# Will this change to a Trainium2 kernel pass its check?

The kernel runs 3 model parts in a row (unet, mamba780, pythia1b) on the 8 cores of one Trainium2 chip. It is written with Tile and Bass and kept as a source tree under src/, which a build step joins into one file. The check builds it, runs it in the instruction-level simulator with the race detector on, and compares the outputs with a reference. The source before the change passes.

## The change

~~~diff
--- a/src/common/project.py
+++ b/src/common/project.py
@@ -1,6 +1,6 @@
 from src.common.exchange import arrival
 ALL = range(10)
-def pieces(k, n, value, cut, width, products):
+def pieces(k, n, value, cut, width, products, aside=None):
     def part(product, chunks, a, b, first, last):
         bank, lhs, rhs, done = product
         for ch in chunks:
@@ -8,7 +8,9 @@
         if last and done is not None:
             mm.then_inc(done, 1)
     k.pe.wait_ge(arrival(k, n, "A"), value)
-    for p in products:
+    for i, p in enumerate(products):
+        if aside and aside[0] == i:
+            aside[1](k)
         part(p, range(8), 0, cut, True, False)
     k.pe.wait_ge(arrival(k, n, "F"), 2 * value)
     for p in products:
--- a/src/mamba/conv.py
+++ b/src/mamba/conv.py
@@ -1,8 +1,7 @@
 from src.common.kernel import ACT, ALU
 TAPS = (3, 4, 0, 1, 2)
 LEFT = 8
-PLACE = (1, 2, 0, 3, 4)
-READY = (2, 3, 1, 7, 8)
+READY = (5, 6, 4, 7, 8)
 def pad(k):
     k.dve.memset(k.sb["gT24"][:], 0.0)
     k.dve.memset(k.sb["uS"][:, :, 0:LEFT], 0.0).then_inc(k.sem("mc.dv"), 1)
@@ -13,7 +12,7 @@
     v.tensor_tensor(k.sb["uS"][:, x, LEFT : LEFT + 384], k.ps[1 + x][:, 0:384], k.sb["Rb"][:], ALU.mult).then_inc(k.sem("mc.dv"), 1)
 def taps(k, x):
     pe, s = k.pe, k.sb
-    pe.wait_ge(k.sem("mc.dv"), 2 + PLACE[x])
+    pe.wait_ge(k.sem("mc.dv"), 2 + x)
     for j in range(4):
         at = LEFT - 3 + j
         mm = pe.matmul(k.ps[1 + x][:, 0:384], s["dg"][:, 4 * TAPS[x] + j], s["uS"][:, x, at : at + 384], start=(j == 0), stop=(j == 3))
--- a/src/mamba/decay.py
+++ b/src/mamba/decay.py
@@ -5,8 +5,8 @@
     s, v, a, dv, ac = k.sb, k.dve, k.act, k.sem("md.dv"), k.sem("md.ac")
     a.wait_ge(k.sem("mp.dv"), 5)
     a.activation(s["na"][:], s["b18"][:, 6:12], ACT.Exp).then_inc(ac, 1)
-    v.wait_ge(k.sem("mj.pe"), 6)
-    v.wait_ge(k.sem("mn.pool"), 1)
+    v.wait_ge(k.sem("mj.pe"), 3)
+    v.wait_ge(k.sem("mn.ac"), 2)
     v.tensor_tensor(blocks(s["dx"][:]), blocks(bank[:, 0:18]), s["rst"][:].unsqueeze(2).to_broadcast([128, 3, 6]), ALU.mult).then_inc(dv, 1)
     v.wait_ge(dv, 1)
     v.tensor_tensor(blocks(s["dx"][:]), blocks(s["dx"][:]), s["b18"][:, 0:6].unsqueeze(1).to_broadcast([128, 3, 6]), ALU.add).then_inc(dv, 1)
@@ -39,13 +39,18 @@
     a.activation(s["er"][:], s["nrl"][:], ACT.Exp, scale=-1.0).then_inc(ac, 1)
     a.activation(s["de"][:], s["de"][:], ACT.Exp).then_inc(ac, 1)
     a.activation(s["et"][:], s["tot"][:], ACT.Exp).then_inc(ac, 1)
-def fades(k, g, bank):
+def factors(k):
+    s, v, dv = k.sb, k.dve, k.sem("md.dv")
+    v.wait_ge(k.sem("md.ac"), 7)
+    v.tensor_tensor(s["f2"][:], s["dt"][:, 0:12], s["de"][:, 0:12], ALU.mult).then_inc(dv, 1)
+    v.wait_ge(dv, 10)
+    v.tensor_tensor(s["f3"][:], s["f2"][:, 0:6], s["et"][:, 6:12], ALU.mult).then_inc(dv, 1)
+def fades(k, g, bank, sem, value):
     s, pe, a, fp, fa = k.sb, k.pe, k.act, k.sem("mf.pe"), k.sem("mf.ac")
     n = 4 if g < 4 else 2
     if g == 0:
-        pe.wait_ge(k.sem("md.dv"), 9)
-    elif g >= 2:
-        pe.wait_ge(fa, 4 * (g - 1))
+        pe.wait_ge(k.sem("md.dv"), 6)
+    pe.wait_ge(k.sem(sem), value)
     pe.matmul(bank[:, 0 : 128 * n], s["eye_bf"][:], s["mask4"][:, 0 : 128 * n], start=True, stop=False)
     for i in range(n):
         q = 4 * g + i
--- a/src/mamba/gate.py
+++ b/src/mamba/gate.py
@@ -1,20 +1,17 @@
 from src.common.kernel import ACT, ALU, BF
 from src.common.turn import columns, turn as turn_blocks
 from src.mamba.config import MINE
-def copy_z(k, c, bank):
+from src.mamba.ssd import CARRIED_DV, INSIDE
+def silu(k, c, bank):
     k.act.wait_ge(k.sem("mj.pe"), 11 - c)
-    k.act.wait_ge(k.sem("mn.pool"), 1)
-    k.act.activation(k.sb["sz"][:, c], bank[:, 0:MINE], ACT.Identity, scale=k.sb["rst"][:, c : c + 1]).then_inc(k.sem("mg.z"), 1)
-def silu(k, c):
-    k.act.wait_ge(k.sem("mg.z"), 3 - c)
-    k.act.activation(k.sb["sz"][:, c], k.sb["sz"][:, c], ACT.Silu).then_inc(k.sem("mg.ac"), 1)
+    k.act.activation(k.sb["sz"][:, c], bank[:, 0:MINE], ACT.Silu, scale=k.sb["rst"][:, c : c + 1]).then_inc(k.sem("mg.ac"), 1)
 def gate(k, c, bank):
     s, v, a = k.sb, k.dve, k.act
-    v.wait_ge(k.sem("ms.pe"), 10 - 2 * c)
+    v.wait_ge(k.sem("ms.pe"), INSIDE[c])
     v.wait_ge(k.sem("mg.ac"), 3 - c)
     y = bank[:, 0:MINE]
     if c:
-        v.wait_ge(k.sem("ms.dv"), 14 - c)
+        v.wait_ge(k.sem("ms.dv"), CARRIED_DV[c])
         v.tensor_tensor(s["ysum"][:, c - 1], y, s["ysum"][:, c - 1], ALU.add).then_inc(k.sem("mg.dv"), 1)
         v.wait_ge(k.sem("mg.dv"), 3 - c)
         y = s["ysum"][:, c - 1]
--- a/src/mamba/norm.py
+++ b/src/mamba/norm.py
@@ -1,9 +1,8 @@
 from src.common.exchange import arrival
 from src.common.kernel import ACT, ALU
-from src.common.roots import by_pool
 from src.mamba.config import CH, CHUNKS, EPS
 GATHER = 4
-SPLIT = (("mn.sqd", range(0, 6)), ("mn.sqa", range(6, 10)))
+SPLIT = (("mn.sqd", range(0, 7)), ("mn.sqa", range(7, 10)))
 def squares(k):
     y, sq = k.sb["yT"], k.sb["sq"]
     for eng in (k.dve, k.act):
@@ -23,11 +22,14 @@
     mm.then_inc(tp, 1)
     v.wait_ge(tp, 1)
     v.tensor_scalar(s["rst"][:], bank[:, 0:3], 1.0 / CH, EPS, ALU.mult, ALU.add).then_inc(dv, 1)
-    k.pool.wait_ge(dv, 1)
-    by_pool(k, s["rst"][:]).then_inc(k.sem("mn.pool"), 1)
+    a, ac, rst = k.act, k.sem("mn.ac"), s["rst"][:]
+    a.wait_ge(dv, 1)
+    a.activation(rst, rst, ACT.Ln).then_inc(ac, 1)
+    a.wait_ge(ac, 1)
+    a.activation(rst, rst, ACT.Exp, scale=-0.5).then_inc(ac, 1)
 def spread(k, bank):
     s, pe, tp = k.sb, k.pe, k.sem("mn.pe")
-    pe.wait_ge(k.sem("mn.pool"), 1)
+    pe.wait_ge(k.sem("mn.ac"), 2)
     for i in range(3):
         mm = pe.matmul(bank[:, 128 * i : 128 * i + 128], s["rst"][:, i : i + 1].to_broadcast([128, 128]), s["eye"][:])
     mm.then_inc(tp, 1)
--- a/src/mamba/plan.py
+++ b/src/mamba/plan.py
@@ -26,9 +26,10 @@
     ("gcol", (P, 17), F32), ("tapc", (P, 20), F32), ("b18", (P, 18), F32), ("skc", (P, 3), F32), ("rst", (P, 3), F32),
     ("dx", (P, 18), F32), ("dl", (P, 18), F32), ("dt", (P, 18), F32), ("da", (P, 18), F32), ("na", (P, 6), F32), ("nrl", (P, 18), F32),
     ("tot", (P, 18), F32), ("er", (P, 18), F32), ("de", (P, 18), F32), ("et", (P, 18), F32), ("ssq", (P, 3), F32),
-    ("rs", (96, 3), F32), ("rs24", (24, 1), F32), ("pickx", (P, 80), F32)])
+    ("rs", (96, 3), F32), ("rs24", (24, 1), F32), ("pickx", (P, 80), F32),
+    ("f2", (P, 12), F32), ("f3", (P, 6), F32)])
 PLAN += pack("UG", 12288, [("pb2", (P, CH), BF)])
-PLAN += pack("MA", 16992, [("rxs", (96, 3, 512), BF)])
+PLAN += pack("MA", 16992, [("rxs", (96, 3, 512), BF), ("vald3", (P, MINE), BF)])
 FIRST = UNET_LOADS
 L_U, L_UX, L_BC, L_BCX, L_Z, L_ZX, L_KP = range(FIRST, FIRST + 7)
 LOADS = FIRST + 7
--- a/src/mamba/proj.py
+++ b/src/mamba/proj.py
@@ -1,14 +1,16 @@
+from src.common.exchange import arrival
 from src.common.project import pieces, whole
 from src.mamba.config import BC, MINE, U
 from src.mamba.norm import GATHER
-def first(k, banks):
+def first(k, banks, aside):
     y, w = k.sb["yT"], k.sb["wub"]
     k.pe.wait_ge(k.sem("mp.w"), 14)
     pieces(k, GATHER, 48, 256, 384, [
-        (bank, lambda ch, at=at: w[:, ch, at : at + 128], lambda ch, a, b: y[:, ch, a:b], k.sem("mj.pe")) for bank, at in zip(banks, (U, BC, BC + 128))])
+        (bank, lambda ch, at=at: w[:, ch, at : at + 128], lambda ch, a, b: y[:, ch, a:b], k.sem("mj.pe")) for bank, at in zip(banks, (U, BC, BC + 128))], (2, aside))
 def dt(k, bank):
     y, w = k.sb["yT"], k.sb["wdt"]
-    k.pe.wait_ge(k.sem("un.y"), 4)
+    for piece, value in (("F", 96), ("B", 48)):
+        k.pe.wait_ge(arrival(k, GATHER, piece), value)
     k.pe.wait_ge(k.sem("mp.w"), 23)
     for i in range(3):
         whole(k, bank[:, 6 * i : 6 * i + 6], lambda ch: y[:, ch, 128 * i : 128 * i + 128], lambda ch: w[:, ch], k.sem("mj.pe"))
--- a/src/mamba/rows.py
+++ b/src/mamba/rows.py
@@ -3,7 +3,7 @@
 from src.common.roots import by_pool
 from src.mamba.config import CH, EPS, INNER, ROWS
 BLOCKS = (2, 1, 0)
-WHO = "ddadaaaaa"
+WHO = "ddaaaaaaa"
 def residual(k):
     s, p = k.sb, k.pool
     p.wait_ge(k.sem("un.y"), 4)
--- a/src/mamba/ssd.py
+++ b/src/mamba/ssd.py
@@ -1,5 +1,8 @@
 from src.common.kernel import ALU, BF
 from src.mamba.config import HEAD, HEADS, MINE
+INSIDE, CARRIED_PE, CARRIED_DV = {2: 5, 1: 8, 0: 9}, {2: 6, 1: 10}, {2: 11, 1: 13}
+FIRST_DV = {2: 6, 1: 8, 0: 10}
+STATE_DV, STATE_PE, COPIED_DV = {2: 5, 1: 7}, {2: 4, 1: 7}, {2: 9, 1: 12}
 def heads(ap):
     return ap.rearrange("p (h e) -> p h e", h=HEADS)
 def over(col, c, n):
@@ -14,8 +17,8 @@
     a.wait_ge(k.sem("ms.pe"), 1)
     a.copy(s["link"][:], bank[:, 0:384]).then_inc(k.sem("ms.ac"), 1)
     v.wait_ge(k.sem("ms.ac"), 1)
-    for c in range(3):
-        v.wait_ge(k.sem("mf.ac"), 6 * c + 6)
+    v.wait_ge(k.sem("mf.ac"), 18)
+    for c in (2, 1, 0):
         e = s["E"][:, 6 * c : 6 * c + 6]
         v.tensor_tensor(e, e, s["link"][:, 128 * c : 128 * c + 128].unsqueeze(1).to_broadcast([128, HEADS, 128]), ALU.mult).then_inc(k.sem("ms.dv"), 1)
 def turn(k):
@@ -31,35 +34,37 @@
     for c in range(2):
         mm = pe.transpose(b5[:, 512 + 128 * c : 640 + 128 * c], s["putT"][:, 128 * c : 128 * c + 128], eye[:])
     mm.then_inc(sp, 1)
+def turned(k, c):
+    b4, b5 = k.ps[4][:].bitcast(BF), k.ps[5][:].bitcast(BF)
+    return heads(b4[:, 512 * c : 512 * c + 384] if c < 2 else b5[:, 0:384])
 def values(k):
     s, v, a, sp, dv = k.sb, k.dve, k.act, k.sem("ms.pe"), k.sem("ms.dv")
-    b4, b5 = k.ps[4][:].bitcast(BF), k.ps[5][:].bitcast(BF)
     a.wait_ge(sp, 3)
-    a.copy(s["put2"][:].rearrange("p c n -> p (c n)"), b5[:, 512:768]).then_inc(k.sem("ms.ac"), 1)
+    a.copy(s["put2"][:].rearrange("p c n -> p (c n)"), k.ps[5][:].bitcast(BF)[:, 512:768]).then_inc(k.sem("ms.ac"), 1)
     v.wait_ge(sp, 2)
-    for c in range(2):
-        v.tensor_tensor(heads(s["vald"][:, c]), heads(b4[:, 512 * c : 512 * c + 384]), over(s["dt"], c, HEAD), ALU.mult).then_inc(dv, 1)
-    v.wait_ge(k.sem("md.ac"), 7)
-    for c in range(2):
-        v.wait_ge(dv, 4 + c)
-        v.tensor_tensor(heads(s["vald2"][:, c]), heads(s["vald"][:, c]), over(s["de"], c, HEAD), ALU.mult).then_inc(dv, 1)
+    v.tensor_tensor(heads(s["vald3"][:]), turned(k, 0), over(s["f3"], 0, HEAD), ALU.mult).then_inc(dv, 1)
+    v.tensor_tensor(heads(s["vald2"][:, 1]), turned(k, 1), over(s["f2"], 1, HEAD), ALU.mult).then_inc(dv, 1)
     v.wait_ge(k.sem("ms.ac"), 2)
-    v.tensor_tensor(heads(s["vald"][:, 2]), heads(b5[:, 0:384]), over(s["dt"], 2, HEAD), ALU.mult).then_inc(dv, 1)
-def states(k, bank1, bank2):
-    s, pe, v, sp, dv = k.sb, k.pe, k.dve, k.sem("ms.pe"), k.sem("ms.dv")
-    pe.wait_ge(dv, 7)
+    v.tensor_tensor(heads(s["vald"][:, 2]), turned(k, 2), over(s["dt"], 2, HEAD), ALU.mult).then_inc(dv, 1)
+def late_values(k, c):
+    s, v, dv = k.sb, k.dve, k.sem("ms.dv")
+    if c == 1:
+        v.tensor_tensor(heads(s["vald2"][:, 0]), turned(k, 0), over(s["f2"], 0, HEAD), ALU.mult).then_inc(dv, 1)
+    v.tensor_tensor(heads(s["vald"][:, c]), turned(k, c), over(s["dt"], c, HEAD), ALU.mult).then_inc(dv, 1)
+def state(k, n, bank):
+    s, pe = k.sb, k.pe
+    pe.wait_ge(k.sem("ms.dv"), STATE_DV[n])
     pe.wait_ge(k.sem("ms.ac"), 2)
-    for c, bank in enumerate((bank1, bank2)):
-        pe.matmul(bank[:, 0:MINE], s["put2"][:, c], s["vald2"][:, c]).then_inc(sp, 1)
-    v.wait_ge(sp, 4)
-    v.tensor_copy(s["S1"][:], bank1[:, 0:MINE]).then_inc(dv, 1)
-    v.tensor_tensor(heads(s["Rb"][:]), heads(bank1[:, 0:MINE]), over(s["et"], 1, HEAD), ALU.mult).then_inc(dv, 1)
-    v.wait_ge(sp, 5)
-    v.wait_ge(dv, 10)
-    v.tensor_tensor(s["S2"][:], s["Rb"][:], bank2[:, 0:MINE], ALU.add).then_inc(dv, 1)
+    terms = ((0, s["vald3"][:]), (1, s["vald2"][:, 1])) if n == 2 else ((0, s["vald2"][:, 0]),)
+    for c, val in terms:
+        mm = pe.matmul(bank[:, 0:MINE], s["put2"][:, c], val, start=(c == 0), stop=(c == n - 1))
+    mm.then_inc(k.sem("ms.pe"), 1)
+def state_copy(k, n, bank):
+    k.dve.wait_ge(k.sem("ms.pe"), STATE_PE[n])
+    k.dve.tensor_copy(k.sb[f"S{n}"][:], bank[:, 0:MINE]).then_inc(k.sem("ms.dv"), 1)
 def inside(k, c, bank):
     s, pe = k.sb, k.pe
-    pe.wait_ge(k.sem("ms.dv"), 8)
+    pe.wait_ge(k.sem("ms.dv"), FIRST_DV[c])
     for m in range(3):
         pe.matmul(bank[:, 128 * m : 128 * m + 128], s["valT"][:, m, 128 * c : 128 * c + 128], s["dskip"][:, m], start=(m == 0), stop=False, skip_group_check=True)
     for h in range(HEADS):
@@ -67,12 +72,9 @@
                        start=False, stop=(h == HEADS - 1), skip_group_check=True)
     mm.then_inc(k.sem("ms.pe"), 1)
 def carried_pe(k, c, bank):
-    k.pe.wait_ge(k.sem("ms.dv"), 11)
-    k.pe.matmul(bank[:, 0:MINE], k.sb["getT"][:, 128 * c : 128 * c + 128], k.sb["S2" if c == 2 else "S1"][:]).then_inc(k.sem("ms.pe"), 1)
+    k.pe.wait_ge(k.sem("ms.dv"), COPIED_DV[c])
+    k.pe.matmul(bank[:, 0:MINE], k.sb["getT"][:, 128 * c : 128 * c + 128], k.sb[f"S{c}"][:]).then_inc(k.sem("ms.pe"), 1)
 def carried_dve(k, c, bank):
-    k.dve.wait_ge(k.sem("ms.pe"), 11 - 2 * c)
+    k.dve.wait_ge(k.sem("ms.pe"), CARRIED_PE[c])
     k.dve.tensor_tensor(heads(k.sb["ysum"][:, c - 1]), heads(bank[:, 0:MINE]), over(k.sb["er"], c, HEAD), ALU.mult).then_inc(k.sem("ms.dv"), 1)
-def carried(k, c, bank):
-    carried_pe(k, c, bank)
-    carried_dve(k, c, bank)
 
--- a/src/schedule.py
+++ b/src/schedule.py
@@ -68,115 +68,121 @@
 def mamba_layer(k, y0):
     b = k.ps
     k.pe.wait_ge(k.sem("pk.ac"), 6)
-    output.turn_rows(k)
     norm.squares(k)
-    proj.first(k, (b[3], b[1], b[2]))
-    proj.dt(k, b[0])
-    norm.sums(k, b[7])
+    output.turn_rows(k, b[5])
+    def aside(k):
+        proj.dt(k, b[0])
+        norm.sums(k, b[7])
+    proj.first(k, (b[3], b[1], b[2]), aside)
+    decay.steps(k, b[0])
+    norm.spread(k, b[6])
+    decay.cumulate(k, b[0])
+    decay.fades(k, 0, b[7], "mn.dv", 1)
+    decay.fades(k, 1, b[0], "md.dv", 8)
+    decay.fades(k, 2, b[6], "mn.dv", 2)
+    m_conv.pad(k)
+    for x in (0, 1, 2):
+        m_conv.scale(k, x)
+    decay.fades(k, 3, b[7], "mf.ac", 4)
+    decay.fades(k, 4, b[0], "mf.ac", 8)
+    decay.factors(k)
+    load_table(k, SILU)
     proj.channels(k, b[4], 128)
-    decay.steps(k, b[0])
+    for x in (0, 1):
+        m_conv.taps(k, x)
+        m_conv.activate(k, x)
+    m_conv.scale(k, 3)
+    k.pe.wait_ge(k.sem("un.y"), 4)
     proj.channels(k, b[5], 256)
-    decay.cumulate(k, b[0])
-    decay.fades(k, 0, b[7])
-    norm.spread(k, b[6])
-    m_conv.pad(k)
-    decay.fades(k, 1, b[0])
-    for x in (2, 0, 1, 3, 4):
-        m_conv.scale(k, x)
-    decay.fades(k, 2, b[7])
-    m_conv.taps(k, 0)
-    decay.fades(k, 3, b[0])
-    m_conv.taps(k, 1)
-    decay.fades(k, 4, b[7])
-    proj.gate(k, b[6], 2, "mn.dv", 2)
-    gate.copy_z(k, 2, b[6])
+    m_conv.scale(k, 4)
     k.pool.wait_ge(k.sem("mj.pe"), 6)
     rows.residual(k)
     output.send_rows(k, y0)
     stream.issue_by(k.pool, k.sem("w.qkv"), pythia.attention(k, "k"))
     rows.repeat(k)
+    k.pe.wait_ge(k.sem("mf.ac"), 16)
+    ssd.link(k, b[7])
     for x in (2, 3, 4):
         m_conv.taps(k, x)
-    load_table(k, SILU)
-    for x in range(5):
         m_conv.activate(k, x)
-    ssd.link(k, b[7])
-    proj.gate(k, b[6], 1, "mg.z", 1)
-    gate.copy_z(k, 1, b[6])
     ssd.turn(k)
     ssd.values(k)
-    k.pe.wait_ge(k.sem("mf.ac"), 16)
-    proj.gate(k, b[6], 0, "mg.z", 2)
-    gate.copy_z(k, 0, b[6])
-    gate.silu(k, 2)
-    k.pe.wait_ge(k.sem("mf.ac"), 18)
-    ssd.states(k, b[7], b[0])
-    for c in (1, 0):
-        gate.silu(k, c)
-    ssd.inside(k, 2, b[4])
-    rows.spread(k, 0, b[1])
-    rows.spread(k, 1, b[2])
-    ssd.carried(k, 2, b[7])
-    gate.gate(k, 2, b[4])
+    proj.gate(k, b[6], 2, "mf.ac", 12)
+    gate.silu(k, 2, b[6])
+    ssd.late_values(k, 1)
+    ssd.state(k, 2, b[0])
+    ssd.state_copy(k, 2, b[0])
+    ssd.inside(k, 2, b[1])
+    ssd.late_values(k, 0)
+    ssd.carried_pe(k, 2, b[2])
+    ssd.carried_dve(k, 2, b[2])
+    ssd.state(k, 1, b[3])
     ssd.inside(k, 1, b[5])
+    ssd.inside(k, 0, b[4])
+    gate.gate(k, 2, b[1])
+    ssd.state_copy(k, 1, b[3])
+    rows.spread(k, 0, b[2], (k.sem("ms.dv"), 11))
+    gate.turn(k, 2, b[6])
+    m_output.partial24(k, b[7])
     ssd.carried_pe(k, 1, b[0])
-    ssd.inside(k, 0, b[3])
-    rows.spread(k, 2, b[1], (k.sem("mr.rx"), 1))
-    gate.turn(k, 2, b[6])
+    k.pe.wait_ge(k.sem("mg.dv"), 1)
+    k.pe.wait_ge(k.sem("mr.rx"), 1)
+    m_output.residual_rows(k, b[1], b[2])
+    proj.gate(k, b[3], 1, "ms.dv", 12)
+    gate.silu(k, 1, b[3])
     ssd.carried_dve(k, 1, b[0])
-    m_output.partial24(k, b[7])
-    k.pe.wait_ge(k.sem("mg.t"), 2)
-    k.pe.wait_ge(k.sem("ms.dv"), 13)
-    m_output.residual_rows(k, b[4], b[6])
     gate.gate(k, 1, b[5])
-    rows.partial_pe(k, 0, b[7], (k.sem("mo.p24"), 1))
-    rows.partial_pe(k, 1, b[5], (k.sem("mg.dv"), 2))
+    m_output.residual_turn(k, b[2])
+    proj.gate(k, b[6], 0, "mg.t", 2)
+    gate.silu(k, 0, b[6])
+    gate.turn(k, 1, b[3])
+    gate.gate(k, 0, b[4])
+    rows.spread(k, 1, b[7], (k.sem("mo.p24"), 1))
+    rows.spread(k, 2, b[1], (k.sem("mo.x"), 3))
+    rows.partial_pe(k, 0, b[0], (k.sem("ms.dv"), 13))
+    rows.copy(k, 0, b[0])
+    gate.turn(k, 0, b[6])
+    load_table(k, SQRT)
+    rows.squares_send(k)
+    rows.partial_pe(k, 1, b[7], (k.sem("mr.rx"), 2))
+    rows.copy(k, 1, b[7])
     p_prep.gains(k)
-    rows.copy(k, 0, b[7])
-    rows.copy(k, 1, b[5])
-    m_output.residual_turn(k, b[0])
-    gate.turn(k, 1, b[1])
-    gate.gate(k, 0, b[3])
-    rows.partial_pe(k, 2, b[4], (k.sem("mo.x"), 3))
-    gate.turn(k, 0, b[2])
-    rows.copy(k, 2, b[4])
-    rows.squares_send(k)
-    rows.partial_pe(k, 3, b[0], (k.sem("mo.x"), 4))
-    rows.copy(k, 3, b[0])
-    load_table(k, SQRT)
-    rows.partial_pe(k, 4, b[3], (k.sem("mg.out"), 3))
-    rows.copy(k, 4, b[3])
 def pythia_layer(k, y1):
     b = k.ps
     k.sp.wait_ge(k.sem("mo.xp"), 1)
     k.sp.wait_ge(k.sem("mg.r24"), 64)
     stream.issue(k, pythia.L_PO, pythia.out(k) + pythia.down(k, 1))
+    k.pe.wait_ge(k.sem("mg.t"), 4)
     m_output.sum24(k, b[6])
+    rows.partial_pe(k, 2, b[2], (k.sem("mo.x"), 4))
+    rows.copy(k, 2, b[2])
+    rows.partial_pe(k, 3, b[5], (k.sem("mg.dv"), 2))
+    rows.copy(k, 3, b[5])
     rows.partial_send(k, 0)
-    rows.partial_pe(k, 5, b[1], (k.sem("mg.t"), 3))
-    rows.copy(k, 5, b[1])
-    rows.partial_send(k, 1)
     p_norm.mean(k, b[6][:, 312:336])
-    rows.partial_pe(k, 6, b[2], (k.sem("mg.t"), 4))
-    rows.copy(k, 6, b[2])
+    rows.partial_pe(k, 4, b[1], (k.sem("mr.rx"), 3))
+    rows.copy(k, 4, b[1])
     rows.squares_scale(k)
     p_norm.variance(k, b[6][:, 336:360])
     load_table(k, EXP)
-    rows.partial_pe(k, 7, b[7], rows.copied(k, 0))
-    rows.partial_pe(k, 8, b[5], rows.copied(k, 1))
+    rows.partial_pe(k, 5, b[3], (k.sem("mg.t"), 3))
+    rows.copy(k, 5, b[3])
+    rows.partial_send(k, 1)
+    rows.partial_pe(k, 6, b[7], rows.copied(k, 1))
+    rows.copy(k, 6, b[7])
+    rows.partial_pe(k, 7, b[0], rows.copied(k, 0))
+    rows.copy(k, 7, b[0])
     p_norm.affine(k, 0, "ha")
     p_norm.affine(k, 1, "hm")
     p_output.begin(k)
-    k.pe.wait_ge(*rows.copied(k, 2))
     for i, out in enumerate((b[4][:, 0:48], b[4][:, 48:96], b[6][:, 0:48])):
         p_qkv.project(k, i, out)
-    rows.copy(k, 7, b[7])
-    rows.copy(k, 8, b[5])
+    rows.partial_pe(k, 8, b[2], rows.copied(k, 2))
+    rows.copy(k, 8, b[2])
     rows.partial_send(k, 2)
     on_rank0_wait(k, "un.rows", GAIN, "y0.ok")
-    k.pe.wait_ge(*rows.copied(k, 3))
+    k.pe.wait_ge(*rows.copied(k, 7))
     p_qkv.finish(k, b[4][:, 0:96], b[6][:, 0:48], b[0])
-    k.pe.wait_ge(*rows.copied(k, 5))
     p_attention.scores(k, b[3], b[1])
     p_attention.softmax(k, b[1])
     ffn.up(k, b[0], range(0, 4))
--- a/src/unet/output.py
+++ b/src/unet/output.py
@@ -13,9 +13,9 @@
     v.wait_ge(o, 2)
     v.scalar_tensor_tensor(s["x1"][:], k.ps[3][:, 0:128], vec[:, BO, 1:2], s["xn1"][:], ALU.add, ALU.add).then_inc(y, 1)
     gather160(k, 4, s["yT"], s["x0"][:, 0:384], s["x1"], CUT, y, 2)
-def turn_rows(k):
+def turn_rows(k, bank):
     pe, v, s, o, y = k.pe, k.dve, k.sb, k.sem("un.o"), k.sem("un.y")
-    bank = k.ps[0][:].bitcast(BF)
+    bank = bank[:].bitcast(BF)
     pe.wait_ge(y, 2)
     turn(k, zip(columns(bank, 5), [*columns(s["x0"][:], 4), s["x1"][:]])).then_inc(o, 1)
     v.wait_ge(o, 3)
~~~

## Review

The diff adds vald3 to the MA pack and f2 and f3 to another pack in src/mamba/plan.py, and it moves many bank uses in src/schedule.py. Question: which byte offsets and neighbours do the packs in src/mamba/plan.py give the new tiles vald3, f2 and f3?

~~~text
$ cat -n src/mamba/plan.py | sed -n '1,75p'
1	from concourse import bass
2	from src.common.arena import pack
3	from src.common.kernel import BF, F32, P
4	from src.mamba.config import BC, CH, CHUNKS, EXTRA, HEADS, LAST, MINE, ROWS, U, WIDTH
5	from src.unet.plan import LOADS as UNET_LOADS
6	KC = CHUNKS + EXTRA
7	PLAN = pack("CONST", 4096, [("tri", (P, 128), F32), ("ones_f", (P, 128), F32), ("mask4", (P, 512), BF), ("mask_f", (P, 512), F32)])
8	PLAN += pack("MW", 0, [("wub", (P, KC, WIDTH), BF), ("wz", (P, KC, MINE), BF), ("wdt", (P, KC, HEADS), BF)])
9	PLAN += pack("CONST", 1632, [("tri_bf", (P, 128), BF), ("dah", (P, 18), BF), ("dal", (P, 18), BF), ("gT24", (P, 3, 32), BF)])
10	PLAN += pack("MO", 0, [("wor", (P, 3, CH), BF)])
11	PLAN += pack("UG", 0, [("rx", (ROWS, 3, CH), BF), ("r24", (96, 2, CH), BF), ("link", (P, 384), BF), ("put2", (P, 2, 128), BF), ("pb", (P, 2, CH), BF),
12	                       ("ssg24", (LAST, 8), F32), ("ssr", (96, 8, 3), F32)])
13	PLAN += pack("UG", 9216, [("yb", (P, 3, 512), BF)])
14	PLAN += pack("UG", 15360, [("p24", (96, 512), BF)])
15	PLAN += pack("MA", 7680, [("rb", (P, 3, CH), BF)])
16	PLAN += pack("UA", 6400, [
17	    ("E", (P, 18, 128), BF), ("vald", (P, 3, MINE), BF), ("vald2", (P, 2, MINE), BF), ("S1", (P, MINE), BF), ("S2", (P, MINE), BF),
18	    ("ysum", (P, 2, MINE), F32)])
19	PLAN += pack("UA", 19456, [("wcol", (P, 10), BF), ("pick", (P, 80), BF)])
20	PLAN += pack("UA", 2560, [("xrow", (LAST, CH), BF), ("xres", (P, 12, LAST), BF)])
21	PLAN += pack("MA", 0, [("sq", (P, CHUNKS, 384), BF)])
22	PLAN += pack("MA", 0, [("sz", (P, 3, MINE), BF), ("mg", (P, 3, MINE), BF), ("gT", (P, 3, 384), BF), ("sqj", (P, MINE), BF)])
23	PLAN += pack("MA", 7680, [("Rb", (P, 384), F32), ("uS", (P, 5, 392), BF), ("valT", (P, 3, 384), BF), ("putT", (P, 384), BF), ("getT", (P, 384), BF)])
24	PLAN += pack("MA", 16992, [
25	    ("dg", (P, 20, 128), BF), ("dskip", (P, 3, 128), BF), ("mvrow", (17, 128), BF), ("trow", (4, 640), BF), ("brow3", (1, 18), BF),
26	    ("gcol", (P, 17), F32), ("tapc", (P, 20), F32), ("b18", (P, 18), F32), ("skc", (P, 3), F32), ("rst", (P, 3), F32),
27	    ("dx", (P, 18), F32), ("dl", (P, 18), F32), ("dt", (P, 18), F32), ("da", (P, 18), F32), ("na", (P, 6), F32), ("nrl", (P, 18), F32),
28	    ("tot", (P, 18), F32), ("er", (P, 18), F32), ("de", (P, 18), F32), ("et", (P, 18), F32), ("ssq", (P, 3), F32),
29	    ("rs", (96, 3), F32), ("rs24", (24, 1), F32), ("pickx", (P, 80), F32)])
30	PLAN += pack("UG", 12288, [("pb2", (P, CH), BF)])
31	PLAN += pack("MA", 16992, [("rxs", (96, 3, 512), BF)])
32	FIRST = UNET_LOADS
33	L_U, L_UX, L_BC, L_BCX, L_Z, L_ZX, L_KP = range(FIRST, FIRST + 7)
34	LOADS = FIRST + 7
35	def _rows(dst, src):
36	    by = src.rearrange("(r q) n -> r q n", q=160)
37	    return [(dst[:, 0:8], src.rearrange("(r q) n -> q r n", q=160)[0:128])] + [(dst[:, 8 + h], by[:, 128 + h : 160 : 2]) for h in range(2)]
38	def _extra(dst, src):
39	    last = src[1408:1440].rearrange("(c h) n -> c h n", h=2)
40	    return [(dst[:, 10], src[1280:1408]), (dst[0:96, 11], src[1440:1536]), (dst[0:16, 12:14], last)]
41	def loads(k):
42	    wub, w = k.sb["wub"], {x: k.ins[f"mamba780_w_{x}"] for x in "zu"}
43	    mine = w["u"][:, bass.ds(k.rank(k.sp) * MINE, MINE)]
44	    out = []
45	    for dst, src in ((wub[:, :, U:BC], mine), (wub[:, :, BC:WIDTH], w["u"][:, 3072:3328]), (k.sb["wz"], w["z"])):
46	        out += [_rows(dst, src[0:1280]), _extra(dst, src)]
47	    return out
48	def dt_loads(k):
49	    dst, src = k.sb["wdt"], k.ins["mamba780_w_dt"]
50	    return _rows(dst, src[0:1280]) + _extra(dst, src)
51	def output_loads(k):
52	    by = k.ins["mamba780_w_o"].rearrange("(m p) n -> p m n", p=128)
53	    return [(k.sb["wor"][:, m], by[:, m]) for m in range(3)]
54	def vectors(k):
55	    s, ins = k.sb, {x: k.ins[f"mamba780_{x}"] for x in ("g_a", "taps", "dt_bias", "a_log", "skip", "g_o")}
56	    g, r = ins["g_a"], s["mvrow"]
57	    by = g[0:1280].rearrange("(r q) -> r q", q=160)
58	    out = [(r[0:8, :], by[:, 0:128], False)]
59	    out += [(r[8 + h : 9 + h, :].rearrange("o (r c) -> o r c", r=8), by[:, 128 + h : 160 : 2].unsqueeze(0), True) for h in range(2)]
60	    out += [(r[10:11, :], g[1280:1408].unsqueeze(0), False), (r[11:12, 0:96], g[1440:1536].unsqueeze(0), False)]
61	    out += [(r[12 + h : 13 + h, 0:16], g[1408 + h : 1440 : 2].unsqueeze(0), True) for h in range(2)]
62	    out += [(r[14:17, :], ins["g_o"].rearrange("(m p) -> m p", p=128), False)]
63	    mine = ins["taps"][:, bass.ds(k.rank(k.act) * MINE, MINE)]
64	    out += [(s["trow"][:, 0:384], mine, False), (s["trow"][:, 384:640], ins["taps"][:, 3072:3328], False)]
65	    return out + [(s["brow3"][:, 6 * i : 6 * i + 6], ins[x].unsqueeze(0), False) for i, x in enumerate(("dt_bias", "a_log", "skip"))]
~~~

Lines 24 to 31 give two MA packs that both begin at 16992, dg first in one and rxs in the other; the diff puts f2 and f3 at the end of the first and vald3 after rxs, so vald3 likely lies on dg. src/mamba/plan.py line 2 imports pack from src/common/arena.py. Question: how does pack align, and where do the arenas start and end?

~~~text
$ cat -n src/common/arena.py | sed -n '1,50p'
1	from contextlib import contextmanager
2	from src.common.kernel import BF, F32, P
3	BASE, END = 16640, 229344
4	SIZES = dict(CONST=8192, UW=33280, UG=23040, UA=19968, MO=9216, PK=49152, MA=27648, MW=29696, YT=7680, SPARE=4832)
5	START, _at = {}, BASE
6	for _name, _size in SIZES.items():
7	    START[_name] = _at
8	    _at += _size
9	assert _at <= END and not any(x % 256 for x in START.values()), START
10	def pack(region, byte, tensors):
11	    rows = []
12	    for name, shape, dtype in tensors:
13	        size = 2 if dtype == BF else 4
14	        for n in shape[1:]:
15	            size *= n
16	        rows.append((name, shape, dtype, region, byte))
17	        byte += (size + 31) // 32 * 32
18	    assert byte <= SIZES[region], (region, name, byte)
19	    return rows
20	def place(k, plan):
21	    for name, shape, dtype, region, byte in plan:
22	        k.sb[name] = k.nc.alloc_sbuf_tensor_at(name, list(shape), dtype, offset=START[region] + byte)
23	def banks(k):
24	    for i in range(8):
25	        k.ps[i] = k.nc.alloc_psum_tensor(f"bank{i}", [P, 512], F32)
26	@contextmanager
27	def section(k, name, ready=(), engines=("pe", "act", "dve", "pool", "sp")):
28	    k.sb.touched, k.ps.touched, done = frozenset(), frozenset(), {}
29	    with k.tc.tile_critical(name=name, done=done):
30	        yield
31	        tiles = [t[:] for t in (*(k.sb[n] for n in sorted(k.sb.touched)), *(k.ps[i] for i in sorted(k.ps.touched)))]
32	        for e in engines:
33	            fin = k.sem(f"{name}.{e}")
34	            getattr(k, e).nop().then_inc(fin, 1)
35	            done[(fin, 1)] = tiles
36	        for sem, tensors in ready:
37	            done[(k.sem(sem), 1)] = [t[:] for t in tensors]
~~~

The lines of src/mamba/plan.py show what it places in the arena MA for the mamba layer. Question: which packs all over src/ place tiles in the arena MA or UA, and at which offsets, so that neighbours of f2, f3 and vald3 are listed?

~~~text
$ grep -rnE 'pack\("(MA|UA)"|"MA"|ARENAS|MA =' src
src/mamba/plan.py:15:PLAN += pack("MA", 7680, [("rb", (P, 3, CH), BF)])
src/mamba/plan.py:16:PLAN += pack("UA", 6400, [
src/mamba/plan.py:19:PLAN += pack("UA", 19456, [("wcol", (P, 10), BF), ("pick", (P, 80), BF)])
src/mamba/plan.py:20:PLAN += pack("UA", 2560, [("xrow", (LAST, CH), BF), ("xres", (P, 12, LAST), BF)])
src/mamba/plan.py:21:PLAN += pack("MA", 0, [("sq", (P, CHUNKS, 384), BF)])
src/mamba/plan.py:22:PLAN += pack("MA", 0, [("sz", (P, 3, MINE), BF), ("mg", (P, 3, MINE), BF), ("gT", (P, 3, 384), BF), ("sqj", (P, MINE), BF)])
src/mamba/plan.py:23:PLAN += pack("MA", 7680, [("Rb", (P, 384), F32), ("uS", (P, 5, 392), BF), ("valT", (P, 3, 384), BF), ("putT", (P, 384), BF), ("getT", (P, 384), BF)])
src/mamba/plan.py:24:PLAN += pack("MA", 16992, [
src/mamba/plan.py:31:PLAN += pack("MA", 16992, [("rxs", (96, 3, 512), BF)])
src/pythia/plan.py:7:PLAN += pack("MA", 0, [("kp", (P, TOK, HEAD), BF)])
src/pythia/plan.py:11:PLAN += pack("UA", 1280, [("y2row", (TOK, 2048), BF)])
src/pythia/plan.py:12:PLAN += pack("UA", 6400, [
src/pythia/plan.py:18:PLAN += pack("MA", 0, [("rv", (P, 8, 2 * TOK), F32), ("po", (P, CHUNKS, TOK), F32), ("ysl", (P, 2, TOK), F32),
src/unet/plan.py:51:    ("warm", (P, 512), BF, "MA", 26496),
src/unet/plan.py:54:    ("ptc", (P, 4, 512), BF, "MA", 12288),
~~~

src/common/arena.py line 17 rounds each tile to 32 bytes, so rxs takes 16992 to 20064 and vald3 20064 to 20832, inside dg at 16992 to 22112; f2 starts at 26144 and f3 ends at 26240, below warm at 26496. The grep listed src/pythia/plan.py lines 7, 11, 12 and 18 in MA and UA. Question: does any of those tiles lie on f2, f3 or vald3?

~~~text
$ cat -n src/pythia/plan.py | sed -n '1,60p'
1	from src.common.arena import pack
2	from src.common.kernel import BF, F32, P
3	from src.mamba.plan import L_KP, LOADS as MAMBA_LOADS
4	from src.pythia.config import CHUNKS, HEAD, NROWS, OWN, TOK, UP
5	PLAN = pack("PK", 0, [("kT", (P, 2, TOK, 128), BF), ("pwq", (P, CHUNKS, HEAD), BF), ("pwk", (P, CHUNKS, HEAD), BF), ("pwv", (P, CHUNKS, HEAD), BF),
6	                      ("vp", (P, TOK, HEAD), BF)])
7	PLAN += pack("MA", 0, [("kp", (P, TOK, HEAD), BF)])
8	PLAN += pack("UW", 0, [("wup", (P, CHUNKS, 128 * UP), BF)])
9	PLAN += [("wdown", (P, UP, 2048), BF, "MW", 0), ("pwo", (P, 2, 2048), BF, "MW", 32768)]
10	PLAN += pack("SPARE", 3584, [("prow", (NROWS, 128), BF), ("pcol", (P, NROWS), F32), ("rot", (64, 64), BF)])
11	PLAN += pack("UA", 1280, [("y2row", (TOK, 2048), BF)])
12	PLAN += pack("UA", 6400, [
13	    ("xT", (P, CHUNKS, TOK), BF), ("ha", (P, CHUNKS, TOK), BF), ("hm", (P, CHUNKS, TOK), BF), ("pgain", (P, 4, CHUNKS, TOK), BF), ("pt1", (P, CHUNKS, TOK), BF),
14	    ("xf", (P, OWN, TOK), F32), ("xsq", (P, OWN, TOK), BF), ("xh", (P, OWN, TOK), BF), ("rsb", (P, TOK), F32), ("lnm", (P, TOK), F32), ("lnr", (P, TOK), F32),
15	    ("dgs", (TOK, TOK), F32), ("qk", (P, 2, 2, TOK), BF), ("vT", (P, 2, TOK), F32), ("prod", (P, 2, TOK), F32), ("sS", (P, TOK), F32),
16	    ("pe1", (TOK, 130), BF), ("pT", (P, TOK), BF), ("dg2", (TOK, 2, TOK), F32), ("rp", (P, 2, TOK), F32), ("mixT", (P, 2, TOK), BF),
17	    ("upb", (P, UP, TOK), F32), ("hid", (P, UP, TOK), BF), ("eye8", (P, 128), BF)])
18	PLAN += pack("MA", 0, [("rv", (P, 8, 2 * TOK), F32), ("po", (P, CHUNKS, TOK), F32), ("ysl", (P, 2, TOK), F32),
19	                          ("y2s", (TOK, HEAD), BF), ("smx", (TOK, 4), F32)])
20	L_VP, L_UP0, L_UP1, L_DN0, L_PO, L_DN1 = range(MAMBA_LOADS, MAMBA_LOADS + 6)
21	def _thirds(dst, src, cuts):
22	    return [(dst[:, a:b], src[:, a:b]) for a, b in zip(cuts, cuts[1:])]
23	def _rows(x):
24	    return x.rearrange("(k p) n -> p k n", p=128)
25	def early(k):
26	    past = k.ins["pythia1b_k_past"].rearrange("b o s e -> s (b o) e")
27	    return [_thirds(k.sb["kp"], past, (0, 8, 16, 24))]
28	def attention(k, names):
29	    return [(k.sb[f"pw{x}"][:], _rows(k.ins[f"pythia1b_w_{x}"])) for x in names]
30	def values(k):
31	    return [_thirds(k.sb["vp"], k.ins["pythia1b_v_past"].rearrange("b o s e -> s (b o) e"), (0, 8, 16, 24))]
32	def up(k, half):
33	    cuts = (0, 3, 6, 8) if half == 0 else (8, 11, 14, 16)
34	    return [_thirds(k.sb["wup"], _rows(k.ins["pythia1b_w_up"]), cuts)]
35	def down(k, half):
36	    cuts = (0, 2, 3, 4) if half == 0 else (4, 6, 7, 8)
37	    return [_thirds(k.sb["wdown"], _rows(k.ins["pythia1b_w_down"]), cuts)]
38	def out(k):
39	    o, w = _rows(k.ins["pythia1b_w_o"]), k.sb["pwo"]
40	    return [[(w[:, 0], o[:, 0]), (w[:, 1, 0:1024], o[:, 1, 0:1024]), (w[:, 1, 1024:2048], o[:, 1, 1024:2048])]]
~~~

f2, f3 and vald3 share no bytes with the MA tiles of src/pythia/plan.py. Line 9 puts wdown at MW 0 and pwo at MW 32768, past the 29696 bytes of MW and so into YT, likely over wz and yT, while the diff moves gate projections 1 and 0 later. Question: what do mo.xp, mo.p24 and the residual functions of src/mamba/output.py wait for and signal?

~~~text
$ cat -n src/mamba/output.py | sed -n '1,60p'
1	from src.common.exchange import to_all
2	from src.common.kernel import ALU, AXIS, BF
3	from src.common.roots import by_act
4	from src.common.turn import columns, turn
5	from src.mamba.config import EPS, INNER, LAST
6	def residual_rows(k, bank_a, bank_b):
7	    s, a = k.sb, k.act
8	    wide, fold, x = bank_a[:].bitcast(BF), bank_b[:].bitcast(BF), s["xrow"]
9	    rows = columns(wide[0:LAST], 8) + columns(fold[0:LAST], 2)
10	    turn(k, [(dst, s["yT"][:, ch, 384 - LAST : 384]) for ch, dst in enumerate(rows)]).then_inc(k.sem("mo.xp"), 1)
11	    by = x[:, 0:1280].rearrange("p (r q) -> p r q", q=160)
12	    a.wait_ge(k.sem("mo.xp"), 1)
13	    a.copy(by[:, :, 0:128], wide[0:LAST, 0:1024].rearrange("p (r q) -> p r q", q=128))
14	    for h in range(2):
15	        a.copy(by[:, :, 128 + h : 160 : 2], fold[0:LAST, 128 * h : 128 * h + 128].rearrange("p (r c) -> p r c", r=8)).then_inc(k.sem("mo.x"), 1)
16	    a.wait_ge(k.sem("mo.x"), 2)
17	    a.copy(x[:, 1280:1536], x[:, 0:256]).then_inc(k.sem("mo.x"), 1)
18	def residual_turn(k, bank):
19	    s, pe, a, x = k.sb, k.pe, k.act, k.sb["xrow"]
20	    turned = bank[:].bitcast(BF)[:, 0 : 12 * LAST]
21	    pe.wait_ge(k.sem("mo.x"), 3)
22	    turn(k, zip(columns(turned, 12, LAST), columns(x[:], 12))).then_inc(k.sem("mo.xp"), 1)
23	    a.wait_ge(k.sem("mo.xp"), 2)
24	    a.copy(s["xres"][:].rearrange("p c t -> p (c t)"), turned).then_inc(k.sem("mo.x"), 1)
25	def partial24(k, bank):
26	    s, pe, a, p = k.sb, k.pe, k.act, k.pool
27	    pe.wait_ge(k.sem("w.mo"), 16 * 3)
28	    pe.wait_ge(k.sem("mg.t"), 1)
29	    for m in range(3):
30	        for n in range(3):
31	            mm = pe.matmul(bank[32 * n : 32 * n + 32, :], s["gT24"][:, m], s["wor"][:, m, 512 * n : 512 * n + 512], start=(m == 0), stop=(m == 2),
32	                           tile_position=(0, 32 * n))
33	    mm.then_inc(k.sem("mo.pe24"), 1)
34	    a.wait_ge(k.sem("mo.pe24"), 1)
35	    a.copy(s["p24"][:], bank[0:96, :]).then_inc(k.sem("mo.p24"), 1)
36	    here, sent = k.sem("mg.r24"), k.sem("mg.l")
37	    p.wait_ge(k.sem("mg.sq"), 1)
38	    to_all(k, s["ssg24"][:].unsqueeze(2), s["ssq"][128 - LAST : 128, 2:3], "R p i -> S p R i", here, sent)
39	    p.wait_ge(k.sem("mo.p24"), 1)
40	    for n in range(3):
41	        to_all(k, s["r24"][:, :, 512 * n : 512 * n + 512], s["p24"][32 * n : 32 * n + LAST, :], "R (h a) c -> S (R a) h c", here, sent, h=2)
42	def sum24(k, bank):
43	    s, pe, v, dv = k.sb, k.pe, k.dve, k.sem("mo.dv24")
44	    bank_s = bank[:, 12 * LAST : 13 * LAST]
45	    pe.wait_ge(k.sem("mg.r24"), 64)
46	    for ch in range(12):
47	        for h in range(2):
48	            mm = pe.matmul(bank[:, LAST * ch : LAST * ch + LAST], s["r24"][:, h, 128 * ch : 128 * ch + 128], s["pick"][0:96, 32 + 24 * h : 56 + 24 * h],
49	                           start=(h == 0), stop=(h == 1))
50	    mm.then_inc(k.sem("mo.pe24"), 1)
51	    v.wait_ge(k.sem("mg.r24"), 64)
52	    v.tensor_reduce(s["rs24"][:], s["ssg24"][:], AXIS.X, ALU.add).then_inc(dv, 1)
53	    v.wait_ge(dv, 1)
54	    v.tensor_scalar(s["dgs"][:], s["eye"][0:LAST, 0:LAST], s["rs24"][:], None, ALU.mult).then_inc(dv, 1)
55	    pe.wait_ge(dv, 2)
56	    pe.matmul(bank_s, s["ones_f"][0:LAST, :], s["dgs"][:]).then_inc(k.sem("mo.pe24"), 1)
57	    v.wait_ge(k.sem("mo.pe24"), 3)
58	    v.tensor_scalar(s["rsb"][:], bank_s, 1.0 / INNER, EPS, ALU.mult, ALU.add).then_inc(dv, 1)
59	    by_act(k, s["rsb"][:], dv, 3, k.sem("mo.rs"), 1)
60	    v.wait_ge(dv, 4)
~~~

residual_rows raises mo.xp to 1 right after its transposes of yT, and the mg.r24 transfers are issued inside partial24, those of p24 after its matmuls; neither point waits for gate projections 1 and 0, which the diff puts behind both. Question: which tiles does the gate projection in src/mamba/proj.py read, and what does it signal?

~~~text
$ cat -n src/mamba/proj.py | sed -n '1,50p'
1	from src.common.project import pieces, whole
2	from src.mamba.config import BC, MINE, U
3	from src.mamba.norm import GATHER
4	def first(k, banks):
5	    y, w = k.sb["yT"], k.sb["wub"]
6	    k.pe.wait_ge(k.sem("mp.w"), 14)
7	    pieces(k, GATHER, 48, 256, 384, [
8	        (bank, lambda ch, at=at: w[:, ch, at : at + 128], lambda ch, a, b: y[:, ch, a:b], k.sem("mj.pe")) for bank, at in zip(banks, (U, BC, BC + 128))])
9	def dt(k, bank):
10	    y, w = k.sb["yT"], k.sb["wdt"]
11	    k.pe.wait_ge(k.sem("un.y"), 4)
12	    k.pe.wait_ge(k.sem("mp.w"), 23)
13	    for i in range(3):
14	        whole(k, bank[:, 6 * i : 6 * i + 6], lambda ch: y[:, ch, 128 * i : 128 * i + 128], lambda ch: w[:, ch], k.sem("mj.pe"))
15	def channels(k, bank, at):
16	    whole(k, bank[:, 0:384], lambda ch: k.sb["wub"][:, ch, U + at : U + at + 128], lambda ch: k.sb["yT"][:, ch], k.sem("mj.pe"))
17	def gate(k, bank, i, sem, value):
18	    y, w = k.sb["yT"], k.sb["wz"]
19	    k.pe.wait_ge(k.sem(sem), value)
20	    whole(k, bank[:, 0:MINE], lambda ch: y[:, ch, 128 * i : 128 * i + 128], lambda ch: w[:, ch], k.sem("mj.pe"))
~~~

The diff keeps the two waits k.sp.wait_ge on mo.xp and mg.r24 and the stream.issue of L_PO in src/schedule.py. Question: what else stands on the k.sp engine in the unchanged schedule before that issue, and where is the load of wdown or down issued?

~~~text
$ cat -n src/schedule.py | sed -n '1,80p'
1	from concourse import mybir
2	from src.common import arena, stream
3	from src.common.exchange import GAIN, PIECES, arrival, on_rank0_wait, sends_done
4	from src.common.kernel import BF
5	from src.common.warm import warm
6	from src.common.tables import EXP, GELU, SILU, SQRT, load_table
7	from src.mamba import conv as m_conv, decay, gate, norm, output as m_output, plan as mamba, prep, proj, rows, ssd
8	from src.pythia import attention as p_attention, ffn, norm as p_norm, output as p_output, plan as pythia, prep as p_prep, qkv as p_qkv
9	from src.unet import attention, conv, load, output, plan as unet
10	from src.unet.config import TAPS
11	def after_sends(k, n, *engs):
12	    for eng in engs:
13	        eng.wait_ge(k.sem(f"agl{n}"), PIECES)
14	def after_gather(k, n, *engs):
15	    for eng in engs:
16	        eng.wait_ge(arrival(k, n, "B"), 16 * (n // 2 + 1))
17	def unet_layer(k):
18	    load.dmas(k)
19	    stream.issue(k, unet.L_C1, unet.taps(k, 1, TAPS[:2]))
20	    q, key = unet.query_key(k, "q"), unet.query_key(k, "k")
21	    load.turn(k)
22	    prep.columns_begin(k)
23	    rows.squares_begin(k)
24	    prep.masks(k)
25	    conv.block1(k)
26	    load.late_dmas(k)
27	    after_gather(k, 0, k.act)
28	    stream.issue_by(k.act, k.sem("w.mo"), mamba.output_loads(k))
29	    prep.dmas(k)
30	    warm(k, 27, k.ps[7])
31	    conv.convolve1(k)
32	    after_gather(k, 0, k.sp)
33	    stream.issue(k, unet.L_C2, unet.taps(k, 2, TAPS) + q[:1])
34	    conv.block2(k)
35	    after_sends(k, 1, k.sp, k.act)
36	    stream.issue(k, unet.L_K, key[:1] + q[1:] + key[1:])
37	    stream.issue_by(k.act, k.sem("w.v"), unet.value(k))
38	    stream.issue_by(k.act, k.sem("w.o"), unet.out(k))
39	    warm(k, 25, k.ps[0])
40	    conv.convolve2(k)
41	    after_sends(k, 1, k.pool)
42	    stream.issue_by(k.pool, k.sem("w.qkv"), pythia.attention(k, "q"))
43	    conv.block3(k)
44	    after_gather(k, 2, k.sp)
45	    stream.issue(k, mamba.L_U, mamba.loads(k))
46	    stream.issue(k, pythia.L_KP, pythia.early(k))
47	    after_gather(k, 2, k.pool)
48	    stream.issue_by(k.pool, k.sem("w.dt"), mamba.dt_loads(k))
49	    stream.issue_by(k.pool, k.sem("w.qkv"), pythia.attention(k, "v"))
50	    prep.columns(k, k.ps[7])
51	    prep.diagonals(k)
52	    warm(k, 24, k.ps[5])
53	    attention.run(k, p_prep.dmas)
54	    conv.send(k, 3, "gB")
55	    prep.gains(k)
56	    k.pe.wait_ge(k.sem("un.h"), 8)
57	    warm(k, 14, k.ps[5])
58	    output.project(k)
59	    prep.late_gains(k)
60	    p_prep.columns(k, k.ps[5])
61	    p_prep.keys(k, (k.ps[0], k.ps[1]), k.ps[7])
62	def mamba_stream(k, y0):
63	    after_gather(k, 4, k.sp)
64	    stream.issue(k, pythia.L_VP, pythia.values(k) + pythia.up(k, 0) + pythia.up(k, 1))
65	    output.own_rows(k, y0)
66	    k.sp.wait_ge(k.sem("mj.pe"), 8)
67	    stream.issue(k, pythia.L_DN0, pythia.down(k, 0))
68	def mamba_layer(k, y0):
69	    b = k.ps
70	    k.pe.wait_ge(k.sem("pk.ac"), 6)
71	    output.turn_rows(k)
72	    norm.squares(k)
73	    proj.first(k, (b[3], b[1], b[2]))
74	    proj.dt(k, b[0])
75	    norm.sums(k, b[7])
76	    proj.channels(k, b[4], 128)
77	    decay.steps(k, b[0])
78	    proj.channels(k, b[5], 256)
79	    decay.cumulate(k, b[0])
80	    decay.fades(k, 0, b[7])
~~~

gate at src/mamba/proj.py lines 17 to 20 reads yT and wz, and line 16 reads wub. src/schedule.py line 66 makes k.sp wait for mj.pe 8 before down half 0; the lines shown hold no wait of k.sp on mj.pe 11. Question: does any other wait or instruction on k.sp, or a wait inside stream.issue, stand before the load of pwo and down half 1?

~~~text
$ grep -rnE 'k\.sp\b|\bsp\.|def issue|mj\.pe|mamba_stream|mamba_layer|pythia_layer|mo\.xp' src
src/mamba/proj.py:8:        (bank, lambda ch, at=at: w[:, ch, at : at + 128], lambda ch, a, b: y[:, ch, a:b], k.sem("mj.pe")) for bank, at in zip(banks, (U, BC, BC + 128))])
src/mamba/proj.py:14:        whole(k, bank[:, 6 * i : 6 * i + 6], lambda ch: y[:, ch, 128 * i : 128 * i + 128], lambda ch: w[:, ch], k.sem("mj.pe"))
src/mamba/proj.py:16:    whole(k, bank[:, 0:384], lambda ch: k.sb["wub"][:, ch, U + at : U + at + 128], lambda ch: k.sb["yT"][:, ch], k.sem("mj.pe"))
src/mamba/proj.py:20:    whole(k, bank[:, 0:MINE], lambda ch: y[:, ch, 128 * i : 128 * i + 128], lambda ch: w[:, ch], k.sem("mj.pe"))
src/mamba/output.py:10:    turn(k, [(dst, s["yT"][:, ch, 384 - LAST : 384]) for ch, dst in enumerate(rows)]).then_inc(k.sem("mo.xp"), 1)
src/mamba/output.py:12:    a.wait_ge(k.sem("mo.xp"), 1)
src/mamba/output.py:22:    turn(k, zip(columns(turned, 12, LAST), columns(x[:], 12))).then_inc(k.sem("mo.xp"), 1)
src/mamba/output.py:23:    a.wait_ge(k.sem("mo.xp"), 2)
src/mamba/decay.py:8:    v.wait_ge(k.sem("mj.pe"), 6)
src/mamba/gate.py:5:    k.act.wait_ge(k.sem("mj.pe"), 11 - c)
src/mamba/plan.py:43:    mine = w["u"][:, bass.ds(k.rank(k.sp) * MINE, MINE)]
src/mamba/conv.py:12:    v.wait_ge(k.sem("mj.pe"), READY[x])
src/schedule.py:32:    after_gather(k, 0, k.sp)
src/schedule.py:35:    after_sends(k, 1, k.sp, k.act)
src/schedule.py:44:    after_gather(k, 2, k.sp)
src/schedule.py:62:def mamba_stream(k, y0):
src/schedule.py:63:    after_gather(k, 4, k.sp)
src/schedule.py:66:    k.sp.wait_ge(k.sem("mj.pe"), 8)
src/schedule.py:68:def mamba_layer(k, y0):
src/schedule.py:93:    k.pool.wait_ge(k.sem("mj.pe"), 6)
src/schedule.py:149:def pythia_layer(k, y1):
src/schedule.py:151:    k.sp.wait_ge(k.sem("mo.xp"), 1)
src/schedule.py:152:    k.sp.wait_ge(k.sem("mg.r24"), 64)
src/schedule.py:210:    with k.tc.If(k.rank(k.sp) == 0):
src/schedule.py:222:        mamba_stream(k, y0)
src/schedule.py:223:        mamba_layer(k, y0)
src/schedule.py:224:        pythia_layer(k, y1)
src/schedule.py:226:        k.sp.wait_ge(*stream.loaded(k, pythia.L_DN1))
src/common/stream.py:7:def issue(k, first, loads):
src/common/stream.py:11:            k.sp.wait_ge(ring(k, i), TURN * (i // RING))
src/common/stream.py:13:            k.sp.dma_start(out=dst, in_=src).then_inc(ring(k, i), 16)
src/common/stream.py:14:def issue_by(eng, sem, parts):
src/unet/output.py:27:    k.sp.wait_ge(k.sem("un.y"), 4)
src/unet/output.py:28:    k.sp.dma_start(out=rows_view(dram)[:, :, 0:MINE], in_=k.sb["xt"][:]).then_inc(k.sem("un.own"), 16)
src/unet/plan.py:65:    dst, src, odd = k.sb[f"w{x}"], k.ins[f"unet_w_{x}"], k.rank(k.sp) % 2
src/unet/load.py:15:    k.sp.dma_start(out=s["xt"][:], in_=ins["unet_x"].rearrange("(i p) c -> p i c", p=128)).then_inc(ld, 16)
src/unet/load.py:16:    k.sp.dma_start(out=s["groups_f"][:], in_=table[:, 128:640]).then_inc(k.sem("in.g"), 16)
~~~

Ahead of this issue the grep shows on k.sp, besides the earlier gather and send waits, un.y 4, mj.pe 8, mo.xp 1, mg.r24 64 and the ring waits of src/common/stream.py line 11; mj.pe 11 is never awaited there. Question: does a wait survive in src/ on mn.pool or mg.z, whose increments the diff removes, and who signals mg.t, mg.dv, mn.dv and mr.rx, which new waits use?

~~~text
$ grep -rnE 'mn\.pool|mg\.z|mg\.t"|mg\.dv|mn\.dv|mn\.ac|mr\.rx"|"mg\.out|mg\.sq' src
src/mamba/norm.py:17:    s, pe, v, tp, dv = k.sb, k.pe, k.dve, k.sem("mn.pe"), k.sem("mn.dv")
src/mamba/norm.py:27:    by_pool(k, s["rst"][:]).then_inc(k.sem("mn.pool"), 1)
src/mamba/norm.py:30:    pe.wait_ge(k.sem("mn.pool"), 1)
src/mamba/norm.py:35:    k.dve.tensor_copy(s["Rb"][:], bank[:, 0:384]).then_inc(k.sem("mn.dv"), 1)
src/mamba/output.py:28:    pe.wait_ge(k.sem("mg.t"), 1)
src/mamba/output.py:37:    p.wait_ge(k.sem("mg.sq"), 1)
src/mamba/decay.py:9:    v.wait_ge(k.sem("mn.pool"), 1)
src/mamba/rows.py:22:    k.act.copy(s["rxs"][:, i], bank[0:96, :]).then_inc(k.sem("mr.rx"), 1)
src/mamba/rows.py:26:    k.pool.wait_ge(k.sem("mg.sq"), 3)
src/mamba/rows.py:41:    for wait in ((k.sem("mg.t"), 2 + x // 3), *waits):
src/mamba/rows.py:65:    for wait in ((k.sem("mr.fin"), j + 1), (k.sem("mr.pool"), 1), (k.sem("mr.rx"), 3)):
src/mamba/gate.py:6:    k.act.wait_ge(k.sem("mn.pool"), 1)
src/mamba/gate.py:7:    k.act.activation(k.sb["sz"][:, c], bank[:, 0:MINE], ACT.Identity, scale=k.sb["rst"][:, c : c + 1]).then_inc(k.sem("mg.z"), 1)
src/mamba/gate.py:9:    k.act.wait_ge(k.sem("mg.z"), 3 - c)
src/mamba/gate.py:18:        v.tensor_tensor(s["ysum"][:, c - 1], y, s["ysum"][:, c - 1], ALU.add).then_inc(k.sem("mg.dv"), 1)
src/mamba/gate.py:19:        v.wait_ge(k.sem("mg.dv"), 3 - c)
src/mamba/gate.py:21:    v.tensor_tensor(s["mg"][:, c], y, s["sz"][:, c], ALU.mult).then_inc(k.sem("mg.out"), 1)
src/mamba/gate.py:22:    a.wait_ge(k.sem("mg.out"), 3 - c)
src/mamba/gate.py:24:        a.wait_ge(k.sem("mg.sq"), 2 - c)
src/mamba/gate.py:25:    a.activation(s["sqj"][:], s["mg"][:, c], ACT.Square, accum_out=s["ssq"][:, c : c + 1]).then_inc(k.sem("mg.sq"), 1)
src/mamba/gate.py:29:    pe.wait_ge(k.sem("mg.out"), n)
src/mamba/gate.py:35:        v.tensor_tensor(s["gT24"][:, :, 0:24], src[:, :, 104:128], gain.to_broadcast([128, 3, 24]), ALU.mult).then_inc(k.sem("mg.t"), 1)
src/mamba/gate.py:36:    v.tensor_tensor(s["gT"][:, :, 128 * c : 128 * c + 128], src, gain.to_broadcast([128, 3, 128]), ALU.mult).then_inc(k.sem("mg.t"), 1)
src/mamba/conv.py:11:    v.wait_ge(k.sem("mn.dv"), 2)
src/schedule.py:91:    proj.gate(k, b[6], 2, "mn.dv", 2)
src/schedule.py:104:    proj.gate(k, b[6], 1, "mg.z", 1)
src/schedule.py:109:    proj.gate(k, b[6], 0, "mg.z", 2)
src/schedule.py:124:    rows.spread(k, 2, b[1], (k.sem("mr.rx"), 1))
src/schedule.py:128:    k.pe.wait_ge(k.sem("mg.t"), 2)
src/schedule.py:133:    rows.partial_pe(k, 1, b[5], (k.sem("mg.dv"), 2))
src/schedule.py:147:    rows.partial_pe(k, 4, b[3], (k.sem("mg.out"), 3))
src/schedule.py:156:    rows.partial_pe(k, 5, b[1], (k.sem("mg.t"), 3))
src/schedule.py:160:    rows.partial_pe(k, 6, b[2], (k.sem("mg.t"), 4))
~~~

The order of k.pe and k.act in the new src/schedule.py rests on gate.gate and gate.turn. Question: what do these functions in src/mamba/gate.py wait for and signal, and can the gate projection on bank 6 behind mg.t 2 block?

~~~text
$ cat -n src/mamba/gate.py | sed -n '1,50p'
1	from src.common.kernel import ACT, ALU, BF
2	from src.common.turn import columns, turn as turn_blocks
3	from src.mamba.config import MINE
4	def copy_z(k, c, bank):
5	    k.act.wait_ge(k.sem("mj.pe"), 11 - c)
6	    k.act.wait_ge(k.sem("mn.pool"), 1)
7	    k.act.activation(k.sb["sz"][:, c], bank[:, 0:MINE], ACT.Identity, scale=k.sb["rst"][:, c : c + 1]).then_inc(k.sem("mg.z"), 1)
8	def silu(k, c):
9	    k.act.wait_ge(k.sem("mg.z"), 3 - c)
10	    k.act.activation(k.sb["sz"][:, c], k.sb["sz"][:, c], ACT.Silu).then_inc(k.sem("mg.ac"), 1)
11	def gate(k, c, bank):
12	    s, v, a = k.sb, k.dve, k.act
13	    v.wait_ge(k.sem("ms.pe"), 10 - 2 * c)
14	    v.wait_ge(k.sem("mg.ac"), 3 - c)
15	    y = bank[:, 0:MINE]
16	    if c:
17	        v.wait_ge(k.sem("ms.dv"), 14 - c)
18	        v.tensor_tensor(s["ysum"][:, c - 1], y, s["ysum"][:, c - 1], ALU.add).then_inc(k.sem("mg.dv"), 1)
19	        v.wait_ge(k.sem("mg.dv"), 3 - c)
20	        y = s["ysum"][:, c - 1]
21	    v.tensor_tensor(s["mg"][:, c], y, s["sz"][:, c], ALU.mult).then_inc(k.sem("mg.out"), 1)
22	    a.wait_ge(k.sem("mg.out"), 3 - c)
23	    if c < 2:
24	        a.wait_ge(k.sem("mg.sq"), 2 - c)
25	    a.activation(s["sqj"][:], s["mg"][:, c], ACT.Square, accum_out=s["ssq"][:, c : c + 1]).then_inc(k.sem("mg.sq"), 1)
26	def turn(k, c, bank):
27	    s, pe, v, n = k.sb, k.pe, k.dve, 3 - c
28	    b = bank[:].bitcast(BF)
29	    pe.wait_ge(k.sem("mg.out"), n)
30	    turn_blocks(k, zip(columns(b, 3), columns(s["mg"][:, c], 3))).then_inc(k.sem("mg.pe"), 1)
31	    v.wait_ge(k.sem("mg.pe"), n)
32	    src = b[:, 0:384].rearrange("p (m t) -> p m t", m=3)
33	    gain = s["gcol"][:, 14:17].unsqueeze(2)
34	    if c == 2:
35	        v.tensor_tensor(s["gT24"][:, :, 0:24], src[:, :, 104:128], gain.to_broadcast([128, 3, 24]), ALU.mult).then_inc(k.sem("mg.t"), 1)
36	    v.tensor_tensor(s["gT"][:, :, 128 * c : 128 * c + 128], src, gain.to_broadcast([128, 3, 128]), ALU.mult).then_inc(k.sem("mg.t"), 1)
~~~

The diff moves rows.spread, rows.partial_pe and rows.copy in src/schedule.py and changes WHO. Question: which semaphores do these functions of src/mamba/rows.py raise, on which engines, and could the new order on k.pe block before gate projection 0?

~~~text
$ cat -n src/mamba/rows.py | sed -n '1,80p'
1	from src.common.exchange import GAIN, deal, on_rank0_wait, to_rank0
2	from src.common.kernel import ALU, AXIS
3	from src.common.roots import by_pool
4	from src.mamba.config import CH, EPS, INNER, ROWS
5	BLOCKS = (2, 1, 0)
6	WHO = "ddadaaaaa"
7	def residual(k):
8	    s, p = k.sb, k.pool
9	    p.wait_ge(k.sem("un.y"), 4)
10	    deal(k, s["rx"][:, :, 0:1280], s["xt"][:, 0:3], "R (S a) i c -> S a i (R c)", k.sem("mr.x"), k.sem("mg.l"))
11	def repeat(k):
12	    k.pool.wait_ge(k.sem("mr.x"), 16)
13	    k.pool.tensor_copy(k.sb["rx"][:, :, 1280:CH], k.sb["rx"][:, :, 0:256]).then_inc(k.sem("mr.dup"), 1)
14	def spread(k, j, bank, *waits):
15	    s, i = k.sb, BLOCKS[j]
16	    for wait in ((k.sem("mr.dup"), 1), *waits):
17	        k.pe.wait_ge(*wait)
18	    for n in range(3):
19	        mm = k.pe.matmul(bank[32 * n : 32 * n + 32, :], s["eye_bf"][0:ROWS, 0:32], s["rx"][:, i, 512 * n : 512 * n + 512], tile_position=(0, 32 * n))
20	    mm.then_inc(k.sem("mr.sp"), 1)
21	    k.act.wait_ge(k.sem("mr.sp"), j + 1)
22	    k.act.copy(s["rxs"][:, i], bank[0:96, :]).then_inc(k.sem("mr.rx"), 1)
23	def squares_begin(k):
24	    k.pool.memset(k.sb["ssr"][:], 1.0)
25	def squares_send(k):
26	    k.pool.wait_ge(k.sem("mg.sq"), 3)
27	    for n in range(3):
28	        deal(k, k.sb["ssr"][32 * n : 32 * n + ROWS], k.sb["ssq"][:], "R (S a) i -> S a R i", k.sem("mr.s"), k.sem("mg.l"))
29	def squares_scale(k):
30	    v, dv, rs = k.dve, k.sem("mr.dv"), k.sb["rs"][:]
31	    v.wait_ge(k.sem("mr.s"), 48)
32	    v.tensor_reduce(rs, k.sb["ssr"][:].rearrange("p r i -> p i r"), AXIS.X, ALU.add).then_inc(dv, 1)
33	    v.wait_ge(dv, 1)
34	    v.tensor_scalar(rs, rs, 1.0 / INNER, EPS, ALU.mult, ALU.add).then_inc(dv, 1)
35	    k.pool.wait_ge(dv, 2)
36	    by_pool(k, rs).then_inc(k.sem("mr.pool"), 1)
37	def copied(k, x):
38	    return k.sem(f"mr.e{WHO[x]}"), WHO[: x + 1].count(WHO[x])
39	def partial_pe(k, x, bank, *waits):
40	    s, pe, i, n = k.sb, k.pe, BLOCKS[x // 3], x % 3
41	    for wait in ((k.sem("mg.t"), 2 + x // 3), *waits):
42	        pe.wait_ge(*wait)
43	    for m in range(3):
44	        mm = pe.matmul(bank[:], s["gT"][:, m, 128 * i : 128 * i + 128], s["wor"][:, m, 512 * n : 512 * n + 512], start=(m == 0), stop=(m == 2))
45	    mm.then_inc(k.sem("mr.pe"), 1)
46	def copy(k, x, bank):
47	    j, n = x // 3, x % 3
48	    eng = {"a": k.act, "d": k.dve}[WHO[x]]
49	    dst = (k.sb["pb"][:, j] if j < 2 else k.sb["pb2"][:])[:, 512 * n : 512 * n + 512]
50	    eng.wait_ge(k.sem("mr.pe"), x + 1)
51	    (eng.copy if WHO[x] == "a" else eng.tensor_copy)(dst, bank[:]).then_inc(copied(k, x)[0], 1)
52	def partial_send(k, j):
53	    k.pool.wait_ge(k.sem("mg.r24"), 64)
54	    for x in range(3 * j, 3 * j + 3):
55	        k.pool.wait_ge(*copied(k, x))
56	    src = k.sb["pb"][:, j] if j < 2 else k.sb["pb2"][:]
57	    deal(k, k.sb["rb"][:, BLOCKS[j]], src, "R (S a) c -> S (R a) c", k.sem(f"mr.r{j}"), k.sem("mr.l"))
58	def finish(k, j, bank, *waits):
59	    s, pe, v, i = k.sb, k.pe, k.dve, BLOCKS[j]
60	    for wait in ((k.sem(f"mr.r{j}"), 16), *waits):
61	        pe.wait_ge(*wait)
62	    for n in range(3):
63	        mm = pe.matmul(bank[32 * n : 32 * n + 32, :], s["pick"][:, 0:32], s["rb"][:, i, 512 * n : 512 * n + 512], tile_position=(0, 32 * n))
64	    mm.then_inc(k.sem("mr.fin"), 1)
65	    for wait in ((k.sem("mr.fin"), j + 1), (k.sem("mr.pool"), 1), (k.sem("mr.rx"), 3)):
66	        v.wait_ge(*wait)
67	    v.scalar_tensor_tensor(s["yb"][0:96, i], bank[0:96, :], s["rs"][:, i : i + 1], s["rxs"][:, i], ALU.mult, ALU.add).then_inc(k.sem("mr.y"), 1)
68	def send(k, dram, j):
69	    out = dram.rearrange("(s a) c -> s a c", s=8)
70	    def moves(r):
71	        return [(out[r, :, 512 * n : 512 * n + 512], k.sb["yb"][32 * n : 32 * n + ROWS, BLOCKS[j]]) for n in range(3)]
72	    k.pool.wait_ge(k.sem("mr.y"), j + 1)
73	    k.act.wait_ge(k.sem("mr.y"), j + 1)
74	    for dst, src in moves(0):
75	        k.act.dma_start(out=dst, in_=src).then_inc(k.sem(f"mo.own{j}"), 16)
76	    to_rank0(k, moves, f"mo.rows{j}")
77	def stored(k, j):
78	    k.pool.wait_ge(k.sem(f"mo.own{j}"), 48)
79	    on_rank0_wait(k, f"mo.rows{j}", GAIN, f"y1.{j}")
~~~

src/ shows mn.pool and mg.z just in places the diff replaces, and src/mamba/gate.py and src/mamba/rows.py show no wait of k.pe that blocks before gate projection 0. Question: in src/mamba/decay.py, do the md.dv counts 6, 8 and 10 of the new fades and factors match the writes, and who still reads bank 0 when fades 1 takes it?

~~~text
$ cat -n src/mamba/decay.py | sed -n '1,62p'
1	from src.common.kernel import ACT, ALU
2	def blocks(ap):
3	    return ap.rearrange("p (c h) -> p c h", c=3)
4	def steps(k, bank):
5	    s, v, a, dv, ac = k.sb, k.dve, k.act, k.sem("md.dv"), k.sem("md.ac")
6	    a.wait_ge(k.sem("mp.dv"), 5)
7	    a.activation(s["na"][:], s["b18"][:, 6:12], ACT.Exp).then_inc(ac, 1)
8	    v.wait_ge(k.sem("mj.pe"), 6)
9	    v.wait_ge(k.sem("mn.pool"), 1)
10	    v.tensor_tensor(blocks(s["dx"][:]), blocks(bank[:, 0:18]), s["rst"][:].unsqueeze(2).to_broadcast([128, 3, 6]), ALU.mult).then_inc(dv, 1)
11	    v.wait_ge(dv, 1)
12	    v.tensor_tensor(blocks(s["dx"][:]), blocks(s["dx"][:]), s["b18"][:, 0:6].unsqueeze(1).to_broadcast([128, 3, 6]), ALU.add).then_inc(dv, 1)
13	    a.wait_ge(dv, 2)
14	    a.activation(s["dl"][:], s["dx"][:], ACT.Abs).then_inc(ac, 1)
15	    a.wait_ge(ac, 2)
16	    a.activation(s["dl"][:], s["dl"][:], ACT.Exp, scale=-1.0).then_inc(ac, 1)
17	    a.wait_ge(ac, 3)
18	    a.activation(s["dl"][:], s["dl"][:], ACT.Ln, bias=1.0).then_inc(ac, 1)
19	    v.wait_ge(ac, 4)
20	    v.scalar_tensor_tensor(s["dt"][:], s["dx"][:], 0.0, s["dl"][:], ALU.max, ALU.add).then_inc(dv, 1)
21	    v.wait_ge(dv, 3)
22	    na = s["na"][:].unsqueeze(1).to_broadcast([128, 3, 6])
23	    v.scalar_tensor_tensor(blocks(s["da"][:]), blocks(s["dt"][:]), -1.0, na, ALU.mult, ALU.mult).then_inc(dv, 1)
24	    v.wait_ge(dv, 4)
25	    v.tensor_copy(s["dah"][:], s["da"][:]).then_inc(dv, 1)
26	    v.wait_ge(dv, 5)
27	    v.tensor_tensor(s["dal"][:], s["da"][:], s["dah"][:], ALU.subtract).then_inc(dv, 1)
28	def cumulate(k, bank):
29	    s, pe, v, a, dv, ac = k.sb, k.pe, k.dve, k.act, k.sem("md.dv"), k.sem("md.ac")
30	    pe.wait_ge(dv, 4)
31	    pe.matmul(bank[:, 0:18], s["tri"][:], s["da"][:])
32	    pe.matmul(bank[:, 18:36], s["ones_f"][:], s["da"][:]).then_inc(k.sem("md.pe"), 1)
33	    v.wait_ge(k.sem("md.pe"), 1)
34	    v.tensor_scalar(s["nrl"][:], bank[:, 0:18], -1.0, None, ALU.mult).then_inc(dv, 1)
35	    v.tensor_copy(s["tot"][:], bank[:, 18:36]).then_inc(dv, 1)
36	    v.wait_ge(dv, 8)
37	    v.tensor_tensor(s["de"][:], s["tot"][:], s["nrl"][:], ALU.add).then_inc(dv, 1)
38	    a.wait_ge(dv, 9)
39	    a.activation(s["er"][:], s["nrl"][:], ACT.Exp, scale=-1.0).then_inc(ac, 1)
40	    a.activation(s["de"][:], s["de"][:], ACT.Exp).then_inc(ac, 1)
41	    a.activation(s["et"][:], s["tot"][:], ACT.Exp).then_inc(ac, 1)
42	def fades(k, g, bank):
43	    s, pe, a, fp, fa = k.sb, k.pe, k.act, k.sem("mf.pe"), k.sem("mf.ac")
44	    n = 4 if g < 4 else 2
45	    if g == 0:
46	        pe.wait_ge(k.sem("md.dv"), 9)
47	    elif g >= 2:
48	        pe.wait_ge(fa, 4 * (g - 1))
49	    pe.matmul(bank[:, 0 : 128 * n], s["eye_bf"][:], s["mask4"][:, 0 : 128 * n], start=True, stop=False)
50	    for i in range(n):
51	        q = 4 * g + i
52	        for term in ("dah", "dal"):
53	            mm = pe.matmul(bank[:, 128 * i : 128 * i + 128], s[term][:, q : q + 1].to_broadcast([128, 128]), s["tri_bf"][:], start=False,
54	                           stop=(i == n - 1 and term == "dal"))
55	    mm.then_inc(fp, 1)
56	    a.wait_ge(fp, g + 1)
57	    for i in range(n):
58	        q = 4 * g + i
59	        a.activation(s["E"][:, q], bank[:, 128 * i : 128 * i + 128], ACT.Exp, bias=s["nrl"][:, q : q + 1]).then_inc(fa, 1)
~~~

In src/mamba/decay.py nrl and tot, the last reads of bank 0 before the fades, carry md.dv to 7 and 8, so fades 1 at 8 is ordered; dal gives 6, de gives 9 and f2 becomes 10, as factors awaits. The warm, rxs and PSUM details were not read in full and remain open. Question for the check: does the race detector report the loads of pwo and down half 1 against gate projections 1 and 0?

## Verdict

1. The diff moves proj.gate 1 and 0 on k.pe from before the states to behind partial24 and residual_rows. They read yT and wz (src/mamba/proj.py 17-20).
2. src/pythia/plan.py line 9 puts wdown at MW 0 (32768 bytes) and pwo at MW 32768. MW has 29696 bytes and YT follows (src/common/arena.py 4), so wdown covers wz and the start of YT, and pwo covers YT from 32768 - 29696 = 3072.
3. Before, all gate projections preceded residual_rows on k.pe, so mo.xp 1 (src/mamba/output.py 10) implied that they were done.
4. Now k.sp still waits for mo.xp 1 and mg.r24 64 (src/schedule.py 151-152). mo.xp 1 is raised before gate 1 and 0; mg.r24 comes from partial24, also ahead of them. The grep shows no k.sp wait on mj.pe above 8. The loads of pwo and down half 1 are therefore unordered with the reads: this should fire.
5. Closed: vald3 (20064 to 20832) lies in dg, not in rxs; taps 0 to 4 precede ssd.turn on k.pe, and the DVE waits for ms.pe 2. f2 and f3 (26144 to 26240) end below warm at 26496.
6. Closed: ms.dv and ms.pe counts fit the new order; md.dv 6, 8 and 10 fit decay.py; mn.pool and mg.z keep no waiter.
7. Still open: pgain over E and vald, and some PSUM bank reuse; both weigh less.

Forecast: data race.

## The check

~~~text
tile_stack_unet_mamba780_pythia1b.py: 39 modules, 1895 lines
E   concourse.bass_interp.WorkerRaceCondition: Worker process crashed during simulation: 1 (exit code 1), 4 (exit code 1), 5 (exit code 1), 7 (exit code 1), 8 (exit code 1)
E   Worker 1 raised bass_rust.RaceCondition: Single-core race (core 0)
E   WRITE(timed_kernel/pwo_224) without proper synchronization with prior op READ(timed_kernel/yT_144) which is PE instruction #1141, but this WRITE is only synchronized with PE instructions through #1114. The current op is SDMA packets on HWDGE queue of SP (qSPDynamicHW) engines 0,1,2,3,4,5,6,7,8,9,10,11,12,13,14,15 (#63 on engine 0).
E   Prior Instruction I-2518 :  PE Matmult out=[dt.float32@bank6_set:[[512, 128], [1, 384]]] in=[dt.bfloat16@timed_kernel/wz_150_set+1536:[[5376, 128], [1, 384]], dt.bfloat16@timed_kernel/yT_144_set+1536:[[3840, 128], [1, 128]]] start_tensor_calc=False stop_tensor_calc=False tile_size=(128, 128) tile_position=(0, 0)  layer=timed_kernel
E   Current Instruction I-2584 :  SP DMACopy wait:S[w4]>=96 out=[dt.bfloat16@timed_kernel/pwo_224_set:[[4096, 128], [1, 2048]]] in=[dt.bfloat16@pythia1b_w_o_set:[[2048, 128], [1, 2048]]] queue=qSPDynamicHW mode=Copy oob_is_err=True cce_op=AluOpType.bypass single_packet=False ant_dge_precooked=True  update:S[w4]+=16 layer=timed_kernel
E   Prior READ AP: PhysicalAccessPattern(ap=[[3840, 128], [1, 128]], offset=1536, dtype=dt.bfloat16, dynamic_ap_info=None, memref='timed_kernel/yT_144', memsetref='timed_kernel/yT_144_set', shape_register=None, bass_ap=None)
E   Current WRITE AP: PhysicalAccessPattern(ap=[[4096, 128], [1, 2048]], offset=0, dtype=dt.bfloat16, dynamic_ap_info=None, memref='timed_kernel/pwo_224', memsetref='timed_kernel/pwo_224_set', shape_register=None, bass_ap=None)
E   Shadow view of prior READ:1342
E   Shadow view of current WRITE:1921
E   Prior Instruction Traceback:
E     File "test_sim_stack_unet_mamba780_pythia1b.py", line 1161, in test_tile_stack_unet_mamba780_pythia1b
E       _rtest()
E     File "test_sim_stack_unet_mamba780_pythia1b.py", line 867, in test_tile_stack_unet_mamba780_pythia1b
E       _ret = tile_stack_unet_mamba780_pythia1b_kernel(tc, ins, outs)
E     File "src/main.py:9, in tile_stack_unet_mamba780_pythia1b_kernel
E       schedule__run(common_kernel__Kernel(tc, ins, outs))
E     File "src/schedule.py:229, in schedule__run
E       schedule__mamba_layer(k, y0)
E     File "src/schedule.py:136, in schedule__mamba_layer
E       mamba_proj__gate(k, b[6], 0, "mg.t", 2)
E     File "src/mamba/proj.py:22, in mamba_proj__gate
E       common_project__whole(k, bank[:, 0:mamba_config__MINE], lambda ch: y[:, ch, 128 * i : 128 * i + 128], lambda ch: w[:, ch], k.sem("mj.pe"))
E     File "src/common/project.py:23, in common_project__whole
E       mm = k.pe.matmul(bank, lhs(ch), rhs(ch), start=(ch == 0), stop=(ch == 9))
E   Current Instruction Traceback:
E     File "test_sim_stack_unet_mamba780_pythia1b.py", line 1161, in test_tile_stack_unet_mamba780_pythia1b
E       _rtest()
E     File "test_sim_stack_unet_mamba780_pythia1b.py", line 867, in test_tile_stack_unet_mamba780_pythia1b
E       _ret = tile_stack_unet_mamba780_pythia1b_kernel(tc, ins, outs)
E     File "src/main.py:9, in tile_stack_unet_mamba780_pythia1b_kernel
E       schedule__run(common_kernel__Kernel(tc, ins, outs))
E     File "src/schedule.py:230, in schedule__run
E       schedule__pythia_layer(k, y1)
E     File "src/schedule.py:154, in schedule__pythia_layer
E       common_stream__issue(k, pythia_plan__L_PO, pythia_plan__out(k) + pythia_plan__down(k, 1))
E     File "src/common/stream.py:13, in common_stream__issue
E       k.sp.dma_start(out=dst, in_=src).then_inc(common_stream__ring(k, i), 16)
E   caused by RuntimeError: in instruction I-2584: OpDebugInfo(OpDebugInfoData { op_name: None, tensorizer_id: None, filename: Some("tile_stack_unet_mamba780_pythia1b.py"), lineno: Some(186), bass_funcname: Some("common_stream__issue"), kernel_name: Some("test_tile_stack_unet_mamba780_pythia1b:timed_kernel"), 
E   (The other workers' errors are in this exception's `raised`, and on stderr.)
1 failed
~~~

## Finding the cause

The check names the write of pwo against the yT read of gate projection 0, synchronized with PE just to instruction 1114 while the read is 1141. Question: in the changed src/, where do the writers of pgain and the waits on mo.xp and mj.pe stand?

~~~text
$ grep -rnE 'pgain|"mo\.xp"|"mj\.pe"|p_prep\.gains|proj\.gate|residual_rows' src
src/mamba/proj.py:9:        (bank, lambda ch, at=at: w[:, ch, at : at + 128], lambda ch, a, b: y[:, ch, a:b], k.sem("mj.pe")) for bank, at in zip(banks, (U, BC, BC + 128))], (2, aside))
src/mamba/proj.py:16:        whole(k, bank[:, 6 * i : 6 * i + 6], lambda ch: y[:, ch, 128 * i : 128 * i + 128], lambda ch: w[:, ch], k.sem("mj.pe"))
src/mamba/proj.py:18:    whole(k, bank[:, 0:384], lambda ch: k.sb["wub"][:, ch, U + at : U + at + 128], lambda ch: k.sb["yT"][:, ch], k.sem("mj.pe"))
src/mamba/proj.py:22:    whole(k, bank[:, 0:MINE], lambda ch: y[:, ch, 128 * i : 128 * i + 128], lambda ch: w[:, ch], k.sem("mj.pe"))
src/mamba/output.py:6:def residual_rows(k, bank_a, bank_b):
src/mamba/output.py:10:    turn(k, [(dst, s["yT"][:, ch, 384 - LAST : 384]) for ch, dst in enumerate(rows)]).then_inc(k.sem("mo.xp"), 1)
src/mamba/output.py:12:    a.wait_ge(k.sem("mo.xp"), 1)
src/mamba/output.py:22:    turn(k, zip(columns(turned, 12, LAST), columns(x[:], 12))).then_inc(k.sem("mo.xp"), 1)
src/mamba/output.py:23:    a.wait_ge(k.sem("mo.xp"), 2)
src/mamba/decay.py:8:    v.wait_ge(k.sem("mj.pe"), 3)
src/mamba/gate.py:6:    k.act.wait_ge(k.sem("mj.pe"), 11 - c)
src/mamba/conv.py:11:    v.wait_ge(k.sem("mj.pe"), READY[x])
src/pythia/norm.py:39:        v.tensor_tensor(t[:, a:b], x[:, 0 : b - a], s["pgain"][:, 2 * i, a:b], ALU.mult).then_inc(done, 1)
src/pythia/norm.py:41:        v.tensor_tensor(h[:, a:b], t[:, a:b], s["pgain"][:, 2 * i + 1, a:b], ALU.add).then_inc(done, 1)
src/pythia/plan.py:13:    ("xT", (P, CHUNKS, TOK), BF), ("ha", (P, CHUNKS, TOK), BF), ("hm", (P, CHUNKS, TOK), BF), ("pgain", (P, 4, CHUNKS, TOK), BF), ("pt1", (P, CHUNKS, TOK), BF),
src/pythia/prep.py:46:        k.dve.tensor_copy(k.sb["pgain"][:, i], src).then_inc(k.sem("pg.dv"), 1)
src/schedule.py:66:    k.sp.wait_ge(k.sem("mj.pe"), 8)
src/schedule.py:98:    k.pool.wait_ge(k.sem("mj.pe"), 6)
src/schedule.py:110:    proj.gate(k, b[6], 2, "mf.ac", 12)
src/schedule.py:130:    m_output.residual_rows(k, b[1], b[2])
src/schedule.py:131:    proj.gate(k, b[3], 1, "ms.dv", 12)
src/schedule.py:136:    proj.gate(k, b[6], 0, "mg.t", 2)
src/schedule.py:149:    p_prep.gains(k)
src/schedule.py:152:    k.sp.wait_ge(k.sem("mo.xp"), 1)
~~~

The grep shows mo.xp 1 at src/schedule.py line 152 as the guard of the k.sp loads, with the yT transposes at line 130 and gate projections 1 and 0 at lines 131 and 136 behind them; pgain is written by k.dve at src/pythia/prep.py line 46. Question: does a wait on the eleventh mj.pe in place of mo.xp 1 order the loads?

The race detector names the load of pwo on the SP queue (src/schedule.py 154) against the yT read of proj.gate 0 on PE (line 136). pwo lies at MW 32768, which is YT 3072, and half 1 of wdown covers wz. k.sp waits for mo.xp 1, raised by residual_rows at line 130, and for mg.r24 64, fed by partial24. The change placed proj.gate 1 and 0 at lines 131 and 136, behind residual_rows; before it, mo.xp 1 implied that they had finished. mj.pe counts 3 for dt, 3 for first, 2 for channels and 3 for gate, 11 in all, and the eleventh comes from proj.gate 0, behind residual_rows on the same engine. A wait for 11 therefore covers the yT reads of both.

~~~diff
--- a/src/schedule.py
+++ b/src/schedule.py
@@ -149,7 +149,7 @@
     p_prep.gains(k)
 def pythia_layer(k, y1):
     b = k.ps
-    k.sp.wait_ge(k.sem("mo.xp"), 1)
+    k.sp.wait_ge(k.sem("mj.pe"), 11)
     k.sp.wait_ge(k.sem("mg.r24"), 64)
     stream.issue(k, pythia.L_PO, pythia.out(k) + pythia.down(k, 1))
     k.pe.wait_ge(k.sem("mg.t"), 4)
~~~

The race between pwo and yT should be gone, since the loads then start after the last gate projection. No deadlock is expected, as proj.gate 0 does not depend on these loads. The kernel likely passes; a different hazard, such as one in PSUM bank reuse that was not read in full, may still appear.

~~~text
tile_stack_unet_mamba780_pythia1b.py: 39 modules, 1895 lines
E   concourse.bass_interp.WorkerRaceCondition: Worker process crashed during simulation: 1 (exit code 1), 2 (exit code 1), 3 (exit code 1), 4 (exit code 1), 5 (exit code 1), 6 (exit code 1), 7 (exit code 1), 8 (exit code 1)
E   Worker 1 raised bass_rust.RaceCondition: Multi-core race on timed_kernel/rb_166: prior op issued by core 0, current op issued by core 1 (detected on core 0)
E   WRITE(timed_kernel/rb_166) without proper synchronization with prior op READ(timed_kernel/getT_186) which is core 0 PE instruction #1104, but this WRITE is only synchronized with core 0 PE instructions through #1103.
E   Prior Instruction I-2455 :  PE Matmult wait:S[ms_dv]>=12 out=[dt.float32@bank0_set:[[512, 128], [1, 384]]] in=[dt.bfloat16@timed_kernel/S1_170_set:[[384, 128], [1, 384]], dt.bfloat16@timed_kernel/getT_186_set+128:[[384, 128], [1, 128]]] start_tensor_calc=True stop_tensor_calc=True tile_size=(128, 128) tile_position=(0, 0)  update:S[ms_pe]++1 layer=timed_kernel
E   Current Instruction I-2652 :  PL RemoteDMABroadcastHostgenTriggerAnt wait:S[mr_ea]>=1 out=[dt.bfloat16@timed_kernel/rb_166_set+3072:[[4608, 128], [1, 1536]]] in=[dt.bfloat16@timed_kernel/pb_161_set:[[3072, 128], [1, 1536]]] contiguous_bytes=3072 remote_sem=209 remote_sem_name=mr_r0 local_sem_update=SyncUpdate(sync_type='semaphore', id=210, ant_name='mr_l', update_mode='sem-add-imm', update_value=16, update_reg=None) src_stride_d=4194304 src_stride_i=262144 src_stride_j=0 dst_stride_s=4194304 dst_stride_i=262144 dst_stride_j=0 dim_i=16 dim_j=1 dst_shared=False cce=0 cce_dtype=0 replica_group_size=8 port_peer_only=False  layer=timed_kernel
E   Prior READ AP: PhysicalAccessPattern(ap=[[384, 128], [1, 128]], offset=128, dtype=dt.bfloat16, dynamic_ap_info=None, memref='timed_kernel/getT_186', memsetref='timed_kernel/getT_186_set', shape_register=None, bass_ap=None)
E   Current WRITE AP: PhysicalAccessPattern(ap=[[4608, 16], [1, 1536]], offset=76800, dtype=dt.bfloat16, dynamic_ap_info=None, memref='timed_kernel/rb_166', memsetref='timed_kernel/rb_166_set', shape_register=None, bass_ap=None)
E   Shadow view of prior READ:1571
E   Shadow view of current WRITE:1977
E   Prior Instruction Traceback:
E     File "test_sim_stack_unet_mamba780_pythia1b.py", line 1161, in test_tile_stack_unet_mamba780_pythia1b
E       _rtest()
E     File "test_sim_stack_unet_mamba780_pythia1b.py", line 867, in test_tile_stack_unet_mamba780_pythia1b
E       _ret = tile_stack_unet_mamba780_pythia1b_kernel(tc, ins, outs)
E     File "src/main.py:9, in tile_stack_unet_mamba780_pythia1b_kernel
E       schedule__run(common_kernel__Kernel(tc, ins, outs))
E     File "src/schedule.py:229, in schedule__run
E       schedule__mamba_layer(k, y0)
E     File "src/schedule.py:127, in schedule__mamba_layer
E       mamba_ssd__carried_pe(k, 1, b[0])
E     File "src/mamba/ssd.py:76, in mamba_ssd__carried_pe
E       k.pe.matmul(bank[:, 0:mamba_config__MINE], k.sb["getT"][:, 128 * c : 128 * c + 128], k.sb[f"S{c}"][:]).then_inc(k.sem("ms.pe"), 1)
E   Current Instruction Traceback:
E     File "test_sim_stack_unet_mamba780_pythia1b.py", line 1161, in test_tile_stack_unet_mamba780_pythia1b
E       _rtest()
E     File "test_sim_stack_unet_mamba780_pythia1b.py", line 867, in test_tile_stack_unet_mamba780_pythia1b
E       _ret = tile_stack_unet_mamba780_pythia1b_kernel(tc, ins, outs)
E     File "src/main.py:9, in tile_stack_unet_mamba780_pythia1b_kernel
E       schedule__run(common_kernel__Kernel(tc, ins, outs))
E     File "src/schedule.py:230, in schedule__run
E       schedule__pythia_layer(k, y1)
E     File "src/schedule.py:161, in schedule__pythia_layer
E       mamba_rows__partial_send(k, 0)
E     File "src/mamba/rows.py:57, in mamba_rows__partial_send
E       common_exchange__deal(k, k.sb["rb"][:, mamba_rows__BLOCKS[j]], src, "R (S a) c -> S (R a) c", k.sem(f"mr.r{j}"), k.sem("mr.l"))
E     File "src/common/exchange.py:7, in common_exchange__deal
E       return k.pool.remote_dma_broadcast_einops(dst, src, remote_sem=arrived, local_sem=local, rearrange=pattern)
E     File "concourse/bass.py", line 830, in remote_dma_broadcast_einops
E   (The other workers' errors are in this exception's `raised`, and on stderr.)
1 failed
~~~

The second output no longer names the first race in the error it prints, and shows core 1 writing rb on core 0 while carried_pe 1 at src/schedule.py line 127 may still read getT, PE being covered through instruction 1103. Question: what is the exact order of gate.turn 2, partial24, carried_pe 1 and state_copy 1, and what uses bank 0 between them?

~~~text
$ cat -n src/schedule.py | sed -n '104,183p'
104	    ssd.link(k, b[7])
105	    for x in (2, 3, 4):
106	        m_conv.taps(k, x)
107	        m_conv.activate(k, x)
108	    ssd.turn(k)
109	    ssd.values(k)
110	    proj.gate(k, b[6], 2, "mf.ac", 12)
111	    gate.silu(k, 2, b[6])
112	    ssd.late_values(k, 1)
113	    ssd.state(k, 2, b[0])
114	    ssd.state_copy(k, 2, b[0])
115	    ssd.inside(k, 2, b[1])
116	    ssd.late_values(k, 0)
117	    ssd.carried_pe(k, 2, b[2])
118	    ssd.carried_dve(k, 2, b[2])
119	    ssd.state(k, 1, b[3])
120	    ssd.inside(k, 1, b[5])
121	    ssd.inside(k, 0, b[4])
122	    gate.gate(k, 2, b[1])
123	    ssd.state_copy(k, 1, b[3])
124	    rows.spread(k, 0, b[2], (k.sem("ms.dv"), 11))
125	    gate.turn(k, 2, b[6])
126	    m_output.partial24(k, b[7])
127	    ssd.carried_pe(k, 1, b[0])
128	    k.pe.wait_ge(k.sem("mg.dv"), 1)
129	    k.pe.wait_ge(k.sem("mr.rx"), 1)
130	    m_output.residual_rows(k, b[1], b[2])
131	    proj.gate(k, b[3], 1, "ms.dv", 12)
132	    gate.silu(k, 1, b[3])
133	    ssd.carried_dve(k, 1, b[0])
134	    gate.gate(k, 1, b[5])
135	    m_output.residual_turn(k, b[2])
136	    proj.gate(k, b[6], 0, "mg.t", 2)
137	    gate.silu(k, 0, b[6])
138	    gate.turn(k, 1, b[3])
139	    gate.gate(k, 0, b[4])
140	    rows.spread(k, 1, b[7], (k.sem("mo.p24"), 1))
141	    rows.spread(k, 2, b[1], (k.sem("mo.x"), 3))
142	    rows.partial_pe(k, 0, b[0], (k.sem("ms.dv"), 13))
143	    rows.copy(k, 0, b[0])
144	    gate.turn(k, 0, b[6])
145	    load_table(k, SQRT)
146	    rows.squares_send(k)
147	    rows.partial_pe(k, 1, b[7], (k.sem("mr.rx"), 2))
148	    rows.copy(k, 1, b[7])
149	    p_prep.gains(k)
150	def pythia_layer(k, y1):
151	    b = k.ps
152	    k.sp.wait_ge(k.sem("mj.pe"), 11)
153	    k.sp.wait_ge(k.sem("mg.r24"), 64)
154	    stream.issue(k, pythia.L_PO, pythia.out(k) + pythia.down(k, 1))
155	    k.pe.wait_ge(k.sem("mg.t"), 4)
156	    m_output.sum24(k, b[6])
157	    rows.partial_pe(k, 2, b[2], (k.sem("mo.x"), 4))
158	    rows.copy(k, 2, b[2])
159	    rows.partial_pe(k, 3, b[5], (k.sem("mg.dv"), 2))
160	    rows.copy(k, 3, b[5])
161	    rows.partial_send(k, 0)
162	    p_norm.mean(k, b[6][:, 312:336])
163	    rows.partial_pe(k, 4, b[1], (k.sem("mr.rx"), 3))
164	    rows.copy(k, 4, b[1])
165	    rows.squares_scale(k)
166	    p_norm.variance(k, b[6][:, 336:360])
167	    load_table(k, EXP)
168	    rows.partial_pe(k, 5, b[3], (k.sem("mg.t"), 3))
169	    rows.copy(k, 5, b[3])
170	    rows.partial_send(k, 1)
171	    rows.partial_pe(k, 6, b[7], rows.copied(k, 1))
172	    rows.copy(k, 6, b[7])
173	    rows.partial_pe(k, 7, b[0], rows.copied(k, 0))
174	    rows.copy(k, 7, b[0])
175	    p_norm.affine(k, 0, "ha")
176	    p_norm.affine(k, 1, "hm")
177	    p_output.begin(k)
178	    for i, out in enumerate((b[4][:, 0:48], b[4][:, 48:96], b[6][:, 0:48])):
179	        p_qkv.project(k, i, out)
180	    rows.partial_pe(k, 8, b[2], rows.copied(k, 2))
181	    rows.copy(k, 8, b[2])
182	    rows.partial_send(k, 2)
183	    on_rank0_wait(k, "un.rows", GAIN, "y0.ok")
~~~

Lines 119 to 127 show state_copy 1 before gate.turn 2 on the DVE, and carried_pe 1 placed behind partial24; bank 0 has its last earlier reader in state_copy 2 at line 114. Question: does carried_pe 1 ahead of partial24 put the read of getT inside what the other cores learn from the mg.r24 transfers?

The detector names core 1's partial_send 0 (src/schedule.py 161) writing rb on core 0 against carried_pe 1 reading getT (line 127). rb starts at MA 7680 and takes 9216 bytes, to 16896, so it lies over the pack of Rb, uS, valT, putT and getT. The sender waits for mg.r24 64 (src/mamba/rows.py 53), the arrivals from every core's partial24; that proves a remote PE only through partial24, here instruction 1103, and getT is read at 1104. The change put carried_pe 1 behind partial24; before it, carried_pe 1 came first. It waits for ms.dv 12, raised by state_copy 1 at line 123, which precedes the DVE writes of gate.turn 2.

~~~diff
--- a/src/schedule.py
+++ b/src/schedule.py
@@ -123,8 +123,8 @@
     ssd.state_copy(k, 1, b[3])
     rows.spread(k, 0, b[2], (k.sem("ms.dv"), 11))
     gate.turn(k, 2, b[6])
+    ssd.carried_pe(k, 1, b[0])
     m_output.partial24(k, b[7])
-    ssd.carried_pe(k, 1, b[0])
     k.pe.wait_ge(k.sem("mg.dv"), 1)
     k.pe.wait_ge(k.sem("mr.rx"), 1)
     m_output.residual_rows(k, b[1], b[2])
~~~

Both races should be gone: the read of getT then precedes partial24 on PE, so mg.r24 64 covers it. No deadlock is expected, since ms.dv 12 is raised before gate.turn 2 on the DVE and the ms.pe counts stay in the same order. The kernel likely passes.

~~~text
tile_stack_unet_mamba780_pythia1b.py: 39 modules, 1895 lines
Relative error of output 0 in the simulator: 2.766e-03
Relative error of output 1 in the simulator: 4.553e-03
Relative error of output 2 in the simulator: 5.439e-03
1 passed
~~~

The fix was run again with one part left out at a time (lines of the changed kernel):
- src/schedule.py:126: needed; without it: E   concourse.bass_interp.DeadlockException: Deadlock detected!
- src/schedule.py:127: needed; without it: E   concourse.bass_interp.WorkerRaceCondition: Worker process crashed during simulation: 1 (exit code 1), 3 (exit code 1), 4 (exit code 1)
- src/schedule.py:152: needed; without it: E   concourse.bass_interp.WorkerRaceCondition: Worker process crashed during simulation: 3 (exit code 1), 4 (exit code 1), 6 (exit code 1), 7 (exit code 1), 8 (exit code 1)

## Why

The change failed on two data races. It put proj.gate 1 and 0 behind residual_rows and partial24, while k.sp loaded pwo, which overlaps yT, after mo.xp 1 and mg.r24 64; the first run named gate 0's read. It also put carried_pe 1 behind partial24, so core 1's send into rb met core 0's read of getT; the second run named it. With mj.pe 11 awaited and carried_pe 1 ahead of partial24, the check passed.

The verdict held. The first try mended only the k.sp wait; for the rb send, mg.r24 64 covered core 0's PE only through partial24.

In these runs, the named overwrites held where the old tile's PE reads stood no later than the PE work behind the awaited semaphore, and raced where they stood after it.

Read before the verdict: src/mamba/plan.py:1-75, src/common/arena.py:1-50, src/pythia/plan.py:1-60, src/mamba/output.py:1-60, src/mamba/proj.py:1-50, src/schedule.py:1-80, src/mamba/gate.py:1-50, src/mamba/rows.py:1-80, src/mamba/decay.py:1-62.
